# Will this change to a Trainium2 kernel pass its check?

The kernel runs 3 model parts in a row (bertb, ebf, cerebras) on the 8 cores of one Trainium2 chip. It is written with Tile and Bass and kept as a source tree under src/, which a build step joins into one file. The check builds it, runs it in the instruction-level simulator with the race detector on, and compares the outputs with a reference. The source before the change passes.

## The change

~~~diff
--- a/src/bertb/attend.py
+++ b/src/bertb/attend.py
@@ -19,7 +19,7 @@
         nc.tensor.wait_ge(att["mx"], j - 1)
     for b in range(2):
         key = 640 * half + 320 * b
-        op = nc.tensor.matmul(banks[:, b, 0:320], k.t[f"q{head}"][0:64, q : q + m], k.t[f"k{head}"][0:64, key : key + 320], start=True, stop=True)
+        op = nc.tensor.matmul(banks[:, b, 0:320], k.t[f"q{head}"][:, q : q + m], k.t[f"k{head}"][:, key : key + 320], start=True, stop=True)
     op.then_inc(att["sc"], 1)
     nc.vector.wait_ge(att["sc"], j + 1)
     nc.vector.tensor_reduce(k.t["pm"][0:m, j % 8 : j % 8 + 1], banks[:, :, 0:320], AX.XY, ALU.max).then_inc(att["mx"], 1)
@@ -109,7 +109,8 @@
     nc, s = k.nc, k.s
     nc.tensor.wait_ge(s.act, n.act)
     nc.tensor.wait_ge(s.dve, n.dve)
-    nc.tensor.wait_ge(s.pool, n.pool)
+    nc.tensor.wait_ge(s.pool, 12)
+    nc.scalar.preload_act_table_set("natural_log_exp_and_others")
     nc.scalar.wait_ge(s.pe, n.pe)
     nc.vector.wait_ge(s.pe, n.pe)
     nc.vector.memset(k.t["mixa"][:, T:], 0.0)
--- a/src/bertb/ffn.py
+++ b/src/bertb/ffn.py
@@ -12,6 +12,7 @@
     nc, s, t = k.nc, k.s, k.t
     wo = [k.u[f"bertb_wo{h}"] for h in range(2)]
     nc.tensor.wait_ge(s.first["own"], 64)
+    nc.tensor.wait_ge(s.first["rows0"], 32)
     nc.tensor.wait_ge(s.att["mx"], 2 * 16)
     for i in ORDER:
         m = TILES[i][1]
--- a/src/bertb/load.py
+++ b/src/bertb/load.py
@@ -1,23 +1,23 @@
 from concourse import bass
 from src.bertb.config import D, SEG0, SEGS, WIN
 from src.bertb.plan import B_DOWN, B_O
-from src.common import vec
-def rows_act(k):
+def first_act(k):
     nc, s, rows = k.nc, k.s, k.t["rows0"]
+    for i, name in enumerate(("bertb_w_q", "bertb_w_k", "bertb_w_v")):
+        nc.scalar.dma_start(out=k.t["wraw"][:, i], in_=k.ins[name][:, :].rearrange("(k p) n -> p k n", p=128)).then_inc(s.first["wqkv"], 16)
     for i, name in enumerate(("bertb_b_q", "bertb_b_k", "bertb_b_v")):
         nc.scalar.dma_start(out=rows[0:1, 192 * i : 192 * i + 192], in_=bass.AP(k.ins[name], 0, [[192, 1], [1, 192]])).then_inc(s.first["row"], 16)
-    for col, name in ((B_O, "bertb_b_o"), (B_DOWN, "bertb_b_down")):
-        nc.scalar.dma_start(out=rows[0:1, col : col + D], in_=bass.AP(k.ins[name], 0, [[D, 1], [1, D]])).then_inc(s.first["row"], 16)
-    vec.load(nc, s, k.ins, k.t["vec_rows"])
-    for i, name in enumerate(("bertb_g_m", "bertb_b_m")):
-        nc.scalar.dma_start(out=k.t["gm_bm"][:, i, :], in_=bass.AP(k.ins[name], 0, [[0, 120], [1, D]])).then_inc(s.first["bcast"], 16)
 def first_sync(k):
-    nc, s, x = k.nc, k.s, k.ins["bertb_x"]
-    for i, name in enumerate(("bertb_w_q", "bertb_w_k", "bertb_w_v")):
-        nc.sync.dma_start(out=k.t["wraw"][:, i], in_=k.ins[name][:, :].rearrange("(k p) n -> p k n", p=128)).then_inc(s.first["wqkv"], 16)
-    tiles = x[:, :].rearrange("(t p) d -> p t d", p=128)
+    nc, s = k.nc, k.s
+    tiles = k.ins["bertb_x"][:, :].rearrange("(t p) d -> p t d", p=128)
     for i in range(5):
         nc.sync.dma_start(out=k.t["xs"][:, 2 * i : 2 * i + 2, :], in_=tiles[:, 2 * i : 2 * i + 2, :]).then_inc(s.first[f"x{i}"], 16)
+def rows_sync(k):
+    nc, s = k.nc, k.s
+    for col, name in ((B_O, "bertb_b_o"), (B_DOWN, "bertb_b_down")):
+        nc.sync.dma_start(out=k.t["rows0"][0:1, col : col + D], in_=bass.AP(k.ins[name], 0, [[D, 1], [1, D]])).then_inc(s.first["rows0"], 16)
+    for i, name in enumerate(("bertb_g_m", "bertb_b_m")):
+        nc.sync.dma_start(out=k.t["gm_bm"][:, i, :], in_=bass.AP(k.ins[name], 0, [[0, 120], [1, D]])).then_inc(s.first["bcast"], 16)
 def own_sync(k, pid):
     nc, s, x, own, pad = k.nc, k.s, k.ins["bertb_x"], k.t["own"], k.dram["xpad"]
     last = SEG0 + 256 * (SEGS - 1) - 4
--- a/src/bertb/output.py
+++ b/src/bertb/output.py
@@ -8,7 +8,4 @@
         for g in range(3):
             row = 512 + 256 * g + 32 * rank
             to_rank0(out[row : row + 32, :], y0[40 * g + 4 : 40 * g + 36, 1, :], "out0")
-        if rank == 0:
-            k.nc.gpsimd.wait_ge(k.s.rx["out0"], SENDS * sum(exchange.engines(r) for r in range(8)))
-        k.nc.gpsimd.wait_ge(k.s.tx, exchange.ARRIVED + SENDS * exchange.engines(rank))
 
--- a/src/bertb/plan.py
+++ b/src/bertb/plan.py
@@ -10,11 +10,11 @@
         ("xT", [128, 6, PAD], BF16, 15360),
         ("wraw", [128, 3, 6, 192], BF16, 30816),
         ("wab", [128, 3, 6, 128], BF16, 37728),
-        ("ka", [65, T], BF16, 42336),
-        ("kb", [65, T], BF16, 44896),
-        ("qa", [65, T], BF16, 47456),
+        ("ka", [128, T], BF16, 42336),
+        ("kb", [128, T], BF16, 44896),
+        ("qa", [128, T], BF16, 47456),
         ("qbn", [64, PAD], BF16, 50016),
-        ("qb", [65, 8 * HALF], BF16, 52608),
+        ("qb", [128, 8 * HALF], BF16, 52608),
         ("vab", [128, 10, 2, 128], BF16, 54080),
         ("recv", [128, 8, LOC], BF16, 59200),
         ("rows0", [1, 2496], BF16, 62144),
--- a/src/bertb/project.py
+++ b/src/bertb/project.py
@@ -3,27 +3,35 @@
 from src.bertb.plan import AB, RAW
 from src.common.types import ACT, ALU
 CHUNKS = ((0, 512), (512, 512), (1024, 256))
-SELECT = 16
+SELECT = 12
+def frames(k, n):
+    nc, s, t = k.nc, k.s, k.t
+    nc.gpsimd.wait_ge(s.pool, n.pool)
+    for name in ("qa", "ka", "kb", "qb"):
+        nc.gpsimd.memset(t[name][64:128, :], 0.0).then_inc(s.pool, 1)
+    nc.gpsimd.wait_ge(s.pool, n.pool + 4)
+    for head in range(2):
+        nc.gpsimd.memset(t["vab"][:, :, head, HEAD:], 1.0).then_inc(s.pool, 1)
+    nc.gpsimd.wait_ge(s.pool, n.pool + 6)
+    for name in ("ka", "kb"):
+        nc.gpsimd.memset(t[name][64:65, :], 1.0).then_inc(s.pool, 1)
+    return n._replace(pool=n.pool + 8)
 def select(k, n):
     nc, s, t = k.nc, k.s, k.t
     h, not_h = 0, 1
-    nc.vector.memset(t["ka"][64:65, :], 1.0).then_inc(s.dve, 1)
-    nc.vector.memset(t["kb"][64:65, :], 1.0).then_inc(s.dve, 1)
-    for head in range(2):
-        nc.vector.memset(t["vab"][:, :, head, HEAD:], 1.0).then_inc(s.dve, 1)
     raw = t["rows0"][0:1, RAW:AB].rearrange("p (i c) -> p i c", i=3)
     ab = t["rows0"][0:1, AB : AB + 384].rearrange("p (i c) -> p i c", i=3)
     par = t["par"]
     pairs = [(t["wab"][:, i], t["wraw"][:, i], 128) for i in range(3)] + [(ab, raw, 1)]
     nc.vector.wait_ge(s.dve, n.dve)
     nc.vector.wait_ge(s.first["wqkv"], 48)
-    nc.vector.wait_ge(s.first["row"], 80)
+    nc.vector.wait_ge(s.first["row"], 48)
     for out, src, p in pairs:
         nc.vector.tensor_scalar(out[:, :, 0:64], src[:, :, 0:64], par[0:p, not_h : not_h + 1], None, ALU.mult).then_inc(s.dve, 1)
     for out, src, p in pairs:
         nc.vector.tensor_copy(out[:, :, 64:128], src[:, :, 64:128]).then_inc(s.dve, 1)
     for i, (out, src, p) in enumerate(pairs):
-        nc.vector.wait_ge(s.dve, n.dve + 5 + i)
+        nc.vector.wait_ge(s.dve, n.dve + 1 + i)
         nc.vector.scalar_tensor_tensor(out[:, :, 0:64], src[:, :, 128:192], par[0:p, h : h + 1], out[:, :, 0:64], ALU.mult, ALU.add).then_inc(s.dve, 1)
     return n._replace(dve=n.dve + SELECT)
 def transposes(k, n, lo, hi):
@@ -47,7 +55,7 @@
 def groups_before(i):
     return i + 3 * (i // 4)
 def evacs(i):
-    return i // 2 + 1 + 3 * (i // 4)
+    return i // 2 + 1 + 3 * (i // 4) + (SELECT if i % 2 == 0 and i >= 4 else 0)
 def chunk(k, n, c):
     nc, s, t = k.nc, k.s, k.t
     lo, size = CHUNKS[c]
@@ -57,14 +65,14 @@
         g = 3 * c + j
         bank = 4 + g % 4
         pe = n.pe + done + g + 1
-        before = n._replace(act=n.act + done // 2 + g, dve=n.dve + done // 2 + g)
+        before = n._replace(act=n.act + done // 2 + g, dve=n.dve + SELECT + done // 2 + g)
         if j == 0:
             nc.tensor.wait_ge(s.act, before.act)
             nc.tensor.wait_ge(s.dve, before.dve)
         elif g >= 4:
             was = n.act + min(4 * ((g - 4) // 3) + 4, 10) // 2 + g - 3
             nc.tensor.wait_ge(s.act, was)
-            nc.tensor.wait_ge(s.dve, was - n.act + n.dve)
+            nc.tensor.wait_ge(s.dve, was - n.act + n.dve + SELECT)
         if j < 2:
             w = 1 - j
             ps = k.arena.bank(bank, 128, size)
@@ -94,11 +102,12 @@
             nc.scalar.copy(out[64:128], v[64:128]).then_inc(s.act, 1)
 def emit(k, n):
     k.nc.tensor.wait_ge(k.s.pool, 4)
-    k.nc.tensor.wait_ge(k.s.dve, n.dve)
     for c in range(3):
         transposes(k, n, 4 * c, min(4 * c + 4, 10))
+        if c == 0:
+            select(k, n._replace(dve=n.dve + 2))
         chunk(k, n, c)
-    return n._replace(pe=n.pe + 19, act=n.act + 14, dve=n.dve + 14)
+    return n._replace(pe=n.pe + 19, act=n.act + 14, dve=n.dve + 14 + SELECT)
 def half_of_b(k, n):
     nc, s, par = k.nc, k.s, k.t["par"]
     nc.vector.memset(k.t["qbn"][:, T:], 0.0).then_inc(s.dve, 1)
--- a/src/cerebras/output.py
+++ b/src/cerebras/output.py
@@ -1,13 +1,10 @@
 from src.cerebras.config import COLS
 from src.common import exchange
 SENDS = 2
-def send(k, n, sent):
+def send(k, n):
     k.nc.gpsimd.wait_ge(k.s.dve, n.dve)
     k.nc.gpsimd.wait_ge(k.s.act, n.act)
     for rank, to_rank0 in exchange.arms(k):
         for i in range(2):
             to_rank0(k.dram["y2"][128 * i : 128 * i + 128, COLS * rank : COLS * rank + COLS], k.t["y2"][:, i, :], "out2")
-        if rank == 0:
-            k.nc.gpsimd.wait_ge(k.s.rx["out2"], SENDS * sum(exchange.engines(r) for r in range(8)))
-        k.nc.gpsimd.wait_ge(k.s.tx, sent(rank) + SENDS * exchange.engines(rank))
 
--- a/src/cerebras/plan.py
+++ b/src/cerebras/plan.py
@@ -24,7 +24,7 @@
             ("qb_raw", [128, T], BF16, 12448),
             ("qb2", [128, 128], BF16, 12960),
             ("vc", [128, 2, T], BF16, 13216),
-            ("mask", [128, 3, T], BF16, 74048),
+            ("mask", [128, 3, T], BF16, 28320),
             ("prob2", [128, 3, T], BF16, 14240),
             ("prob2T", [128, 3, 2, 128], BF16, 15776),
             ("mix_own", [128, 384], BF16, 17312),
--- a/src/common/consts.py
+++ b/src/common/consts.py
@@ -17,8 +17,9 @@
             ("stat", [128, 32], F32, 3968),
         ],
     )
+def load_id(nc, s, t):
+    nc.sync.dma_start(out=t["pid"][:], in_=bass.AP(nc.partition_id_tensor, 0, [[0, 128], [1, 1]])).then_inc(s.first["pid"], 16)
 def emit(nc, s, n, t):
-    nc.sync.dma_start(out=t["pid"][:], in_=bass.AP(nc.partition_id_tensor, 0, [[0, 128], [1, 1]])).then_inc(s.first["pid"], 16)
     nc.vector.memset(t["vec_rows"][:], 0.0).then_inc(s.dve, 1)
     nc.vector.memset(t["ones"][:], 1.0).then_inc(s.dve, 1)
     nc.vector.memset(t["par"][:, 4:5], -0.5).then_inc(s.dve, 1)
--- a/src/common/exchange.py
+++ b/src/common/exchange.py
@@ -16,6 +16,13 @@
                 out_ap=out, in_ap=in_, remote_sem=k.s.rx[sem], local_sem=k.s.tx, pid=to.pnc, routing_id=to.rid, dma_engine_mask=mask
             )
         yield rank, send
+def finish(k, broadcasts, sends):
+    for arm in k.nc.gpsimd.switch_core_id(n=128):
+        rank = arm.logical % N_CORE
+        if rank == 0:
+            for sem, count in sends:
+                k.nc.gpsimd.wait_ge(k.s.rx[sem], count * sum(engines(r) for r in range(N_CORE)))
+        k.nc.gpsimd.wait_ge(k.s.tx, ARRIVED * broadcasts + engines(rank) * sum(count for _, count in sends))
 def engines(rank):
     return 16 if rank < 4 else 8
 
--- a/src/common/sems.py
+++ b/src/common/sems.py
@@ -12,7 +12,7 @@
     tx: object
 ATT = ("sc", "mx", "nm", "rw", "rc", "st", "ex", "av", "mv")
 RX = ("mix0", "key0", "key1", "val0", "val1", "hand", "mix2", "row2", "stat2", "sum2", "out0", "out1", "out2", "seg2")
-FIRST = ("pid", "wqkv", "x0", "x1", "x2", "x3", "x4", "vec", "row", "xpad", "own", "bcast", "pbpad", "row1", "row2", "vec2", "xs2", "ebf_bias0", "ebf_bias1")
+FIRST = ("pid", "wqkv", "x0", "x1", "x2", "x3", "x4", "vec", "row", "rows0", "xpad", "own", "bcast", "pbpad", "row1", "row2", "vec2", "xs2", "ebf_bias0", "ebf_bias1")
 def alloc(tc):
     new = tc.alloc_semaphore
     return Sems(
--- a/src/common/vec.py
+++ b/src/common/vec.py
@@ -16,11 +16,11 @@
         c += n
     raise KeyError(name)
 def load(nc, s, ins, rows):
-    nc.scalar.wait_ge(s.dve, 1)
+    nc.sync.wait_ge(s.dve, 1)
     for name, n in COLUMNS:
         if name and name not in BY_CORE:
             c = column(name)
-            nc.scalar.dma_start(out=rows[c % 128 : c % 128 + n, c // 128, :], in_=bass.AP(ins[name], 0, [[128, n], [1, 128]])).then_inc(
+            nc.sync.dma_start(out=rows[c % 128 : c % 128 + n, c // 128, :], in_=bass.AP(ins[name], 0, [[128, n], [1, 128]])).then_inc(
                 s.first["vec"], 16
             )
 def transpose(nc, s, n, arena, rows, ident, vec, bank):
--- a/src/ebf/gate.py
+++ b/src/ebf/gate.py
@@ -4,13 +4,13 @@
 from src.common.vec import column
 from src.ebf.config import CH, EPS, LOC
 ORDER = tuple(range(12, 24)) + tuple(range(12))
-SUM_AT, SQ_AT = 18, 24
+SUM_AT = 18
 def up(k, n):
     nc, s, t = k.nc, k.s, k.t
     bias = cols(t["vec"], column("ebf_b_in"), 24)
     for i, h in enumerate(ORDER):
         if i == SUM_AT:
-            sum_channels(k, n, t["uT"], 4, n.act + 12)
+            sum_channels(k, n)
             center(k, n)
         w = k.u[f"ebf_in{h // 6}"]
         if h % 6 == 0:
@@ -25,15 +25,12 @@
         nc.scalar.wait_ge(s.pe, n.pe + i + 1 + (i >= SUM_AT))
         dst = t["uT"][:, h - 12, :] if h >= 12 else t["aT"][:, h, :]
         nc.scalar.activation(out=dst, in_=ps, func=ACT.Gelu_apprx_tanh, bias=bias[h]).then_inc(s.act, 1)
-    nc.tensor.wait_ge(s.dve, n.dve + 3)
-    sum_channels(k, n, t["sq"], 5, 0)
     scale(k, n)
-    return n._replace(pe=n.pe + 26, act=n.act + 24, dve=n.dve + 19, pool=n.pool + 1)
-def sum_channels(k, n, x, bank, act):
-    if act:
-        k.nc.tensor.wait_ge(k.s.act, act)
+    return n._replace(pe=n.pe + 27, act=n.act + 24, dve=n.dve + 20, pool=n.pool + 1)
+def sum_channels(k, n):
+    k.nc.tensor.wait_ge(k.s.act, n.act + 12)
     ones = k.t["ones"][:, 0:128]
-    accumulate(k.nc, k.arena.bank(bank, 128, LOC), [(ones, x[:, c, :]) for c in range(12)]).then_inc(k.s.pe, 1)
+    accumulate(k.nc, k.arena.bank(4, 128, LOC), [(ones, k.t["uT"][:, c, :]) for c in range(12)]).then_inc(k.s.pe, 1)
 def everywhere(stat):
     return stat.unsqueeze(1).broadcast_to([128, 12, LOC])
 def center(k, n):
@@ -46,17 +43,25 @@
     nc.vector.tensor_tensor(t["sq"][:], t["cT"][:], t["cT"][:], ALU.mult).then_inc(s.dve, 1)
 def scale(k, n):
     nc, s, t = k.nc, k.s, k.t
+    nc.tensor.wait_ge(s.dve, n.dve + 3)
+    var = k.arena.bank(5, LOC, 1)
+    accumulate(nc, var, [(t["sq"][:, c, :], t["ones"][:, 0:1]) for c in range(12)]).then_inc(s.pe, 1)
     nc.vector.wait_ge(s.pe, n.pe + 26)
-    nc.vector.tensor_scalar(t["mean_g"][:], k.arena.bank(5, 128, LOC), 1.0 / CH, EPS, ALU.mult, ALU.add).then_inc(s.dve, 1)
+    nc.vector.tensor_scalar(t["var_g"][:, 0:1], var, 1.0 / CH, EPS, ALU.mult, ALU.add).then_inc(s.dve, 1)
     nc.gpsimd.wait_ge(s.dve, n.dve + 4)
-    nc.gpsimd.tensor_tensor(t["rstd_g"][:], t["mean_g"][:], t["par"][:, 4:5].broadcast_to([128, LOC]), ALU.pow).then_inc(s.pool, 1)
+    nc.gpsimd.tensor_tensor(t["var_g"][:, 1:2], t["var_g"][:, 0:1], t["par"][0:LOC, 4:5], ALU.pow).then_inc(s.pool, 1)
     nc.vector.wait_ge(s.pool, n.pool + 1)
-    nc.vector.tensor_tensor(t["cT"][:], t["cT"][:], everywhere(t["rstd_g"][:]), ALU.mult).then_inc(s.dve, 1)
+    nc.vector.tensor_scalar(t["diag_g"][:], t["ident"][0:LOC, 0:LOC], t["var_g"][:, 1:2], None, ALU.mult).then_inc(s.dve, 1)
+    nc.tensor.wait_ge(s.dve, n.dve + 5)
+    rstd = k.arena.bank(4, 128, LOC)
+    accumulate(nc, rstd, [(t["ones_f"][0:LOC, :], t["diag_g"][:])]).then_inc(s.pe, 1)
+    nc.vector.wait_ge(s.pe, n.pe + 27)
+    nc.vector.tensor_tensor(t["cT"][:], t["cT"][:], everywhere(rstd), ALU.mult).then_inc(s.dve, 1)
     gain, bias = cols(t["vec"], column("ebf_g_s"), 12), cols(t["vec"], column("ebf_b_s"), 12)
-    nc.vector.wait_ge(s.dve, n.dve + 5)
+    nc.vector.wait_ge(s.dve, n.dve + 6)
     for c in range(12):
         nc.vector.tensor_scalar(t["uT"][:, c, :], t["cT"][:, c, :], gain[c], bias[c], ALU.mult, ALU.add).then_inc(s.dve, 1)
-    nc.vector.wait_ge(s.dve, n.dve + 17)
+    nc.vector.wait_ge(s.dve, n.dve + 18)
     for side, edge in ((2, slice(0, 4)), (3, slice(LOC - 4, LOC))):
         nc.vector.tensor_scalar(t["uT"][:, :, edge], t["uT"][:, :, edge], t["par"][:, side : side + 1], None, ALU.mult).then_inc(s.dve, 1)
 
--- a/src/ebf/output.py
+++ b/src/ebf/output.py
@@ -1,13 +1,10 @@
 from src.common import exchange
 SENDS = 3
-def send(k, n, sent):
+def send(k, n):
     k.nc.gpsimd.wait_ge(k.s.dve, n.dve)
     k.nc.gpsimd.wait_ge(k.s.act, n.act)
     for rank, to_rank0 in exchange.arms(k):
         for g in range(3):
             row = 256 * g + 32 * rank
             to_rank0(k.dram["y1"][row : row + 32, :], k.t["y1"][32 * g : 32 * g + 32, :], "out1")
-        if rank == 0:
-            k.nc.gpsimd.wait_ge(k.s.rx["out1"], SENDS * sum(exchange.engines(r) for r in range(8)))
-        k.nc.gpsimd.wait_ge(k.s.tx, sent(rank) + SENDS * exchange.engines(rank))
 
--- a/src/ebf/plan.py
+++ b/src/ebf/plan.py
@@ -9,7 +9,7 @@
 PE_VALUES = PE_KEYS + 6
 PE_QUERIES = PE_VALUES + 2
 PE_GATE = PE_QUERIES + 6
-PE_CONV = PE_GATE + 26
+PE_CONV = PE_GATE + 27
 PE_GATE_OUT = PE_CONV + 3
 PE_ATTEND = PE_GATE_OUT + 6
 PE_PROJECT = PE_ATTEND + 2
@@ -34,10 +34,12 @@
             ("cT", [128, 12, LOC], BF16, 15392),
             ("sq", [128, 12, LOC], BF16, 18272),
             ("mean_g", [128, LOC], F32, 21152),
-            ("rstd_g", [128, LOC], F32, 21632),
+            ("var_g", [LOC, 2], F32, 21632),
+            ("diag_g", [LOC, LOC], F32, 27840),
             ("gated", [128, 12, MID], BF16, 22112),
             ("pairT", [128, 12, MID], BF16, 24576),
-            ("mT", [128, 12, OWN], BF16, 27040),
+            ("mT", [128, 12, OWN], BF16, 15392),
+            ("ones_f", [128, 128], F32, 27328),
             ("prob", [128, 2, D], BF16, 29344),
             ("probT", [128, 2, 6, 128], BF16, 32416),
             ("key_all", [128, 8, 6, OWN], BF16, 35648),
@@ -48,15 +50,15 @@
             ("key_own", [128, 6, OWN], BF16, 58496),
             ("value_own", [OWN, D], BF16, 59648),
             ("qT", [128, 6, LOC], BF16, 61184),
-            ("x2", [OWN, D], BF16, 62624),
-            ("xhat2", [OWN, D], BF16, 64160),
-            ("h2T", [128, 6, OWN], BF16, 65696),
-            ("hid1T", [128, 12, OWN], BF16, 66848),
-            ("y1", [OWN, D], BF16, 69152),
-            ("hand_all", [128, 8, 6, 32], BF16, 70688),
-            ("max_sum", [LOC, 24], F32, 73760),
-            ("sel", [LOC, OWN], BF16, 73856),
-            ("ha_own", [128, 6, OWN], BF16, 66848),
+            ("x2", [OWN, D], BF16, 62720),
+            ("xhat2", [OWN, D], BF16, 64256),
+            ("h2T", [128, 6, OWN], BF16, 65792),
+            ("hid1T", [128, 12, OWN], BF16, 66944),
+            ("y1", [OWN, D], BF16, 61184),
+            ("hand_all", [128, 8, 6, 32], BF16, 69248),
+            ("max_sum", [LOC, 24], F32, 27232),
+            ("sel", [LOC, OWN], BF16, 27040),
+            ("ha_own", [128, 6, OWN], BF16, 66944),
             ("xhat3", [32, D], BF16, 54080),
             ("hand_own", [128, 6, 32], BF16, 58496),
         ],
--- a/src/ebf/taps.py
+++ b/src/ebf/taps.py
@@ -12,8 +12,9 @@
     diagonals(k, "dg3", column("ebf_merge_taps"), 3)
     return n._replace(pool=n.pool + 13)
 def select(k, n):
+    k.nc.gpsimd.memset(k.t["ones_f"][:], 1.0).then_inc(k.s.pool, 1)
     k.nc.gpsimd.tensor_copy(k.t["sel"][:].rearrange("p (g q) -> p g q", g=3), own(k.t["ident"][0:LOC, 0:LOC])).then_inc(k.s.pool, 1)
-    return n._replace(pool=n.pool + 1)
+    return n._replace(pool=n.pool + 2)
 def diagonals(k, out, first, taps):
     t, shape = k.t, [128, taps, 128]
     for c in range(12):
--- a/src/schedule.py
+++ b/src/schedule.py
@@ -36,20 +36,22 @@
 def bertb(k, pid):
     nc, s, t = k.nc, k.s, k.t
     n = Counts()
+    consts.load_id(nc, s, t)
+    load.first_act(k)
     load.first_sync(k)
     n = consts.emit(nc, s, n, t)
-    load.rows_act(k)
+    load.rows_sync(k)
     load.own_sync(k, pid)
-    nc.sync.wait_ge(s.dve, 1)
+    vec.load(nc, s, k.ins, t["vec_rows"])
     cer_load.columns(k, pid)
     ebf_load.position_bias(k)
     stream.load(nc, s, [u for u in k.u.values() if u.after <= bertb_plan.PE_OUT])
-    n = project.select(k, n)
+    n = project.frames(k, n)
     n = project.emit(k, n)
     n = project.half_of_b(k, n)
+    n = attend.emit(k, n)
     n = vec.transpose(nc, s, n, k.arena, t["vec_rows"], t["ident"], t["vec"], 0)
     n = taps.gate(k, n)
-    n = attend.emit(k, n)
     n = attend.windows_of_a(k, n)
     nc.gpsimd.wait_ge(s.att["mv"], len(attend.CHUNKS))
     nc.gpsimd.wait_ge(s.pool, n.pool)
@@ -64,14 +66,14 @@
     ffn.up(k, n)
     n = ffn.down(k, before_up)
     n = ffn.norm_m(k, n)
-    output.send(k, n)
+    n = taps.select(k, n)
     return n
 def ebf(k, n, pid):
     n = norm_in.emit(k, n)
-    n = taps.select(k, n)
     n = ebf_project.keys(k, n)
     n = ebf_project.values(k, n)
     ebf_project.send(k, n)
+    output.send(k, n)
     n = ebf_project.queries(k, n)
     n = gate.up(k, n)
     n = conv.taps(k, n)
@@ -86,11 +88,11 @@
     before_up = n
     mlp.up(k, n)
     n = mlp.down(k, before_up)
-    sent = lambda rank: exchange.ARRIVED * 5 + output.SENDS * exchange.engines(rank)
-    ebf_output.send(k, n, sent)
+    n = hand.emit(k, n)
+    ebf_output.send(k, n)
+    return n
+def cerebras(k, n, pid):
     n = cer_load.masks(k, n)
-    return hand.emit(k, n)
-def cerebras(k, n, pid):
     cer_load.residual(k, pid)
     n = cer_project.gains(k, n)
     n = cer_project.emit(k, n)
@@ -100,8 +102,8 @@
     n = cer_mlp.up(k, n)
     n = cer_mlp.down(k, n)
     n = cer_mlp.total(k, n)
-    sent = lambda rank: exchange.ARRIVED * 11 + (output.SENDS + ebf_output.SENDS) * exchange.engines(rank)
-    cer_output.send(k, n, sent)
+    cer_output.send(k, n)
+    exchange.finish(k, 11, (("out0", output.SENDS), ("out1", ebf_output.SENDS), ("out2", cer_output.SENDS)))
 def store(tc, outs, dram):
     nc = tc.nc
     with tc.If(nc.partition_id() == 0):
~~~

## Review

The diff moves vec.transpose after attend.emit in src/schedule.py, swaps n.pool for the constant 12 in src/bertb/attend.py and adds a rows0 wait in src/bertb/ffn.py. Starting from the changed wait on s.pool, what does attend.py wait for, and what do the functions around it read?

~~~text
$ cat -n src/bertb/attend.py | sed -n '60,135p'
60	    if e >= RING:
61	        nc.scalar.wait_ge(att["av"], e - RING + 1)
62	    nc.scalar.activation(out=k.t["pt"][:, e % RING, 0:nq], in_=k.arena.bank(4 + e % 2, 128, nq), func=ACT.Exp).then_inc(att["ex"], 1)
63	def product(k, c, i):
64	    nc, att = k.nc, k.s.att
65	    head, _, nq = CHUNKS[c]
66	    e = N_KEY * c + i
67	    nc.tensor.wait_ge(att["ex"], e + 1)
68	    if i == 0:
69	        nc.tensor.wait_ge(att["mv"], c)
70	    nc.tensor.matmul(
71	        k.arena.bank(7, 128, nq), k.t["vab"][:, i, "ab".index(head), :], k.t["pt"][:, e % RING, 0:nq], start=i == 0, stop=i == N_KEY - 1
72	    ).then_inc(att["av"], 1)
73	def inverse(k, n, c):
74	    nc, s, att, t = k.nc, k.s, k.s.att, k.t
75	    nq = CHUNKS[c][2]
76	    nc.scalar.wait_ge(att["av"], N_KEY * (c + 1))
77	    if c:
78	        nc.scalar.wait_ge(att["mv"], c)
79	    nc.scalar.activation(out=t["rinv"][:, 0:nq], in_=k.arena.bank(7, 64, nq, row0=64), func=ACT.Ln).then_inc(s.act, 1)
80	    nc.scalar.wait_ge(s.act, n.act + 2 * c + 1)
81	    nc.scalar.activation(out=t["rinv"][:, 0:nq], in_=t["rinv"][:, 0:nq], func=ACT.Exp, scale=-1.0).then_inc(s.act, 1)
82	def mix(k, n, c):
83	    nc, s, att, t = k.nc, k.s, k.s.att, k.t
84	    head, q0, nq = CHUNKS[c]
85	    num, rinv = k.arena.bank(7, 64, nq), t["rinv"][:, 0:nq]
86	    nc.vector.wait_ge(s.act, n.act + 2 * c + 2)
87	    if head == "a":
88	        nc.vector.tensor_tensor(t["mixa"][:, q0 : q0 + nq], num, rinv, ALU.mult).then_inc(att["mv"], 1)
89	        return
90	    dve = n.dve + 2 * (c - 3)
91	    for half in range(2):
92	        nc.vector.tensor_scalar(t["kept"][:, half, 0:nq], rinv, t["par"][0:64, 1 - half : 2 - half], None, ALU.mult).then_inc(s.dve, 1)
93	    for half in range(2):
94	        nc.vector.wait_ge(s.dve, dve + 1 + half)
95	        out = t["send"][64:128]
96	        if q0 == 0:
97	            out, by = out[:, :, 32 * half : 32 * half + 32], lambda ap: ap.rearrange("p (r q) -> p r q", r=8)
98	        else:
99	            out = out[:, :, 64:].rearrange("p r (g q) -> p g r q", g=3)[:, :, :, 20 * half : 20 * half + 20]
100	            by = lambda ap: ap.rearrange("p (g r q) -> p g r q", g=3, r=8)
101	        op = nc.vector.tensor_tensor(out, by(num), by(t["kept"][:, half, 0:nq]), ALU.mult)
102	    op.then_inc(att["mv"], 1)
103	def items(c):
104	    out = [(score, c, u, half) for u in range(len(units(c))) for half in range(2)]
105	    for u in range(len(units(c))):
106	        out.insert(min(len(out), 2 * u + 4 + u), (turn, c, u))
107	    return out
108	def emit(k, n):
109	    nc, s = k.nc, k.s
110	    nc.tensor.wait_ge(s.act, n.act)
111	    nc.tensor.wait_ge(s.dve, n.dve)
112	    nc.tensor.wait_ge(s.pool, n.pool)
113	    nc.scalar.wait_ge(s.pe, n.pe)
114	    nc.vector.wait_ge(s.pe, n.pe)
115	    nc.vector.memset(k.t["mixa"][:, T:], 0.0)
116	    def run(item):
117	        f, c, u = item[0], item[1], item[2]
118	        f(k, *item[1:])
119	        if f is score and item[3] == 1:
120	            negate(k, c, u)
121	    for item in items(0):
122	        run(item)
123	    row_copy(k, 0)
124	    for c in range(len(CHUNKS)):
125	        ahead = items(c + 1) if c + 1 < len(CHUNKS) else []
126	        turned(k, c, 0)
127	        turned(k, c, 1)
128	        for i in range(N_KEY):
129	            exponential(k, c, i)
130	            for item in ahead[len(ahead) * i // 9 : len(ahead) * (i + 1) // 9] if i < 9 else []:
131	                run(item)
132	            product(k, c, i)
133	            if i + 2 < N_KEY:
134	                turned(k, c, i + 2)
135	            if i == N_KEY - 2 and ahead:
~~~

Lines 110 to 114 showed attend.emit waiting on s.act, s.dve and s.pool before its tensor work; product reads vab at line 71 and writes bank 7. The diff widens score to every row of the q and k tiles it reads and moves vec.transpose behind this function. Which banks and rows do score, negate, turn and row_copy touch, and on what waits?

~~~text
$ cat -n src/bertb/attend.py | sed -n '1,60p'
1	from src.bertb.config import SEG0, T
2	from src.bertb.project import windows
3	from src.common.types import ACT, ALU, AX
4	CHUNKS = (("a", 0, 256), ("a", 256, 512), ("a", 768, 512), ("b", 256, 480), ("b", 0, 256))
5	N_KEY = T // 128
6	N_UNIT = sum(-(-q // 128) for _, _, q in CHUNKS)
7	RING = 4
8	def units(c):
9	    _, q0, nq = CHUNKS[c]
10	    return [(q0 + u, min(128, nq - u)) for u in range(0, nq, 128)]
11	def unit0(c):
12	    return sum(len(units(i)) for i in range(c))
13	def score(k, c, u, half):
14	    nc, att = k.nc, k.s.att
15	    head, (q, m) = CHUNKS[c][0], units(c)[u]
16	    j = 2 * (unit0(c) + u) + half
17	    banks = k.arena.bank(2 * (j % 2), m, 1024).rearrange("p (b x) -> p b x", b=2)
18	    if j >= 2:
19	        nc.tensor.wait_ge(att["mx"], j - 1)
20	    for b in range(2):
21	        key = 640 * half + 320 * b
22	        op = nc.tensor.matmul(banks[:, b, 0:320], k.t[f"q{head}"][0:64, q : q + m], k.t[f"k{head}"][0:64, key : key + 320], start=True, stop=True)
23	    op.then_inc(att["sc"], 1)
24	    nc.vector.wait_ge(att["sc"], j + 1)
25	    nc.vector.tensor_reduce(k.t["pm"][0:m, j % 8 : j % 8 + 1], banks[:, :, 0:320], AX.XY, ALU.max).then_inc(att["mx"], 1)
26	def negate(k, c, u):
27	    nc, att = k.nc, k.s.att
28	    m, g = units(c)[u][1], unit0(c) + u
29	    nc.vector.wait_ge(att["mx"], 2 * g + 2)
30	    if g >= 4:
31	        nc.vector.wait_ge(att["rw"], g - 3)
32	    nc.vector.tensor_reduce(k.t["nm"][0:m, g % 4 : g % 4 + 1], k.t["pm"][0:m, 2 * g % 8 : 2 * g % 8 + 2], AX.X, ALU.max, negate=True).then_inc(att["nm"], 1)
33	def turn(k, c, u):
34	    nc, att = k.nc, k.s.att
35	    m, g = units(c)[u][1], unit0(c) + u
36	    nc.tensor.wait_ge(att["nm"], g + 1)
37	    if u == 0:
38	        nc.tensor.wait_ge(att["rc"], c)
39	    row = k.arena.bank(6, 1, m, 128 * u, row0=64)
40	    nc.tensor.matmul(row, k.t["nm"][0:m, g % 4 : g % 4 + 1], k.t["ident"][0:m, 0:m], start=True, stop=True).then_inc(att["rw"], 1)
41	def row_copy(k, c):
42	    head, q0, nq = CHUNKS[c]
43	    k.nc.scalar.wait_ge(k.s.att["rw"], unit0(c + 1))
44	    k.nc.scalar.copy(k.t[f"q{head}"][64:65, q0 : q0 + nq], k.arena.bank(6, 1, nq, row0=64)).then_inc(k.s.att["rc"], 1)
45	def turned(k, c, i):
46	    nc, att = k.nc, k.s.att
47	    head, q0, nq = CHUNKS[c]
48	    e = N_KEY * c + i
49	    if i == 0:
50	        nc.tensor.wait_ge(att["rc"], c + 1)
51	    if e >= 2:
52	        nc.tensor.wait_ge(att["ex"], e - 1)
53	    nc.tensor.matmul(
54	        k.arena.bank(4 + e % 2, 128, nq), k.t[f"k{head}"][:, 128 * i : 128 * i + 128], k.t[f"q{head}"][:, q0 : q0 + nq], start=True, stop=True
55	    ).then_inc(att["st"], 1)
56	def exponential(k, c, i):
57	    nc, att = k.nc, k.s.att
58	    nq, e = CHUNKS[c][2], N_KEY * c + i
59	    nc.scalar.wait_ge(att["st"], e + 1)
60	    if e >= RING:
~~~

Score of lines 17 to 25 fills banks 0 to 3, freed by att mx, and row_copy writes row 64 of a q tile after att rw. Since vec.transpose with bank 0 now follows attend.emit in the diff, what does vec.transpose wait for before it writes that bank, and who copies the result out?

~~~text
$ cat -n src/common/vec.py | sed -n '1,45p'
1	from concourse import bass
2	COLUMNS = [
3	    ("bertb_b_up", 24), ("ebf_g_a", 6), ("ebf_b_a", 6), ("ebf_g_g", 6), ("ebf_b_g", 6), ("ebf_b_q", 6), ("ebf_b_k", 6),
4	    ("ebf_b_in", 24), ("ebf_b_o", 6), ("ebf_b_out", 6), ("bertb_g_a", 6), ("bertb_b_a", 6), ("ebf_g_m", 6), ("ebf_b_m", 6), (None, 8),
5	    ("ebf_g_s", 12), ("ebf_b_s", 12), ("ebf_taps", 84), ("ebf_b_mup", 12), (None, 8),
6	    ("ebf_merge_taps", 36), ("cerebras_g_a", 12), ("cerebras_b_a", 12), ("cerebras_g_m", 12), ("cerebras_b_m", 12),
7	    ("cerebras_b_q", 2), ("cerebras_b_k", 2), ("cerebras_b_up", 6), (None, 34),
8	]
9	BY_CORE = ("cerebras_b_q", "cerebras_b_k")
10	N_DMA = sum(name is not None for name, _ in COLUMNS) - len(BY_CORE)
11	def column(name):
12	    c = 0
13	    for other, n in COLUMNS:
14	        if other == name:
15	            return c
16	        c += n
17	    raise KeyError(name)
18	def load(nc, s, ins, rows):
19	    nc.scalar.wait_ge(s.dve, 1)
20	    for name, n in COLUMNS:
21	        if name and name not in BY_CORE:
22	            c = column(name)
23	            nc.scalar.dma_start(out=rows[c % 128 : c % 128 + n, c // 128, :], in_=bass.AP(ins[name], 0, [[128, n], [1, 128]])).then_inc(
24	                s.first["vec"], 16
25	            )
26	def transpose(nc, s, n, arena, rows, ident, vec, bank):
27	    nc.tensor.wait_ge(s.first["vec"], 16 * N_DMA)
28	    nc.tensor.wait_ge(s.first["vec2"], 64)
29	    for i in range(3):
30	        nc.tensor.transpose(arena.bank16(bank, 128, 128, 128 * i), rows[:, i, :], ident[:]).then_inc(s.pe, 1)
31	    nc.vector.wait_ge(s.pe, n.pe + 3)
32	    nc.vector.tensor_copy(vec[:], arena.bank16(bank, 128, 384)).then_inc(s.dve, 1)
33	    return n._replace(pe=n.pe + 3, dve=n.dve + 1)
~~~

Lines 27 to 32 show the PE waiting for vec and vec2 alone, and the vector engine copying bank 0 out under s.dve; bank 0 is free by PE order, since turn waits for nm 16 after mx 32. In the ffn.py hunk the PE waits on own, rows0 and mx: which banks does that function write next, and does it wait for the copy of bank 0?

~~~text
$ cat -n src/bertb/ffn.py | sed -n '1,72p'
1	from src.bertb.config import D, EPS, LOC, TILES
2	from src.bertb.plan import B_DOWN, B_O
3	from src.common import norm, stream, transpose
4	from src.common.types import ACT, ALU
5	from src.common.vec import column
6	ORDER = (1, 0)
7	def pair(k, bank, m):
8	    return k.arena.bank(bank, m, 1024).rearrange("p (b x) -> p b x", b=2)[:, :, 0:384]
9	def halves(ap):
10	    return ap.rearrange("p (b x) -> p b x", b=2)
11	def project(k, n):
12	    nc, s, t = k.nc, k.s, k.t
13	    wo = [k.u[f"bertb_wo{h}"] for h in range(2)]
14	    nc.tensor.wait_ge(s.first["own"], 64)
15	    nc.tensor.wait_ge(s.att["mx"], 2 * 16)
16	    for i in ORDER:
17	        m = TILES[i][1]
18	        for b in range(2):
19	            ps = pair(k, 2 * i, m)[:, b]
20	            nc.tensor.matmul(ps, t["ident"][0:m, 0:m], t["own"][0:m, i, 384 * b : 384 * b + 384], start=True, stop=False)
21	            nc.tensor.matmul(ps, t["ones"][0:1, 0:m], t["rows0"][0:1, B_O + 384 * b : B_O + 384 * b + 384], start=False, stop=False)
22	    for w in wo:
23	        stream.arrived(nc.tensor, s, w)
24	    nc.tensor.wait_ge(s.rx["mix0"], 16)
25	    for i in ORDER:
26	        first, m = TILES[i]
27	        for r in range(8):
28	            for b in range(2):
29	                op = nc.tensor.matmul(
30	                    pair(k, 2 * i, m)[:, b], t["recv"][:, r, first : first + m], wo[r % 2].tensor[:, r // 2, 384 * b : 384 * b + 384], start=False, stop=r == 7
31	                )
32	        op.then_inc(s.pe, 1)
33	    return n._replace(pe=n.pe + 2)
34	def norm_a(k, n):
35	    nc, s, t = k.nc, k.s, k.t
36	    gain = [t["vec"][:, column("bertb_g_a") + c : column("bertb_g_a") + c + 1] for c in range(6)]
37	    bias = [t["vec"][:, column("bertb_b_a") + c : column("bertb_b_a") + c + 1] for c in range(6)]
38	    for o, i in enumerate(ORDER):
39	        m = TILES[i][1]
40	        nc.vector.wait_ge(s.pe, n.pe - 1 + o)
41	        norm.stats(nc, s, n.dve + 3 * o, n.pool + 3 * o, pair(k, 2 * i, m), t["stat"], m, 16 * i, EPS, t["par"])
42	    for o, i in enumerate(ORDER):
43	        m = TILES[i][1]
44	        nc.scalar.wait_ge(s.pool, n.pool + 3 * o + 3)
45	        norm.normalize(nc, s, halves(t["zhat"][0:m, i, :]), pair(k, 2 * i, m), t["stat"], m, 16 * i)
46	    for o, i in enumerate(ORDER):
47	        first, m = TILES[i]
48	        outs = [t["x1T"][:, c, first : first + m] for c in range(6)]
49	        nc.tensor.wait_ge(s.act, n.act + o + 1)
50	        transpose.to_psum(nc, s, k.arena, t["zhat"][:, i, :], t["ident"], m, (4 + 2 * o, 5 + 2 * o))
51	        nc.vector.wait_ge(s.pe, n.pe + 2 * o + 1)
52	        transpose.out_dve(nc, s, k.arena, outs, gain, bias, m, 4 + 2 * o)
53	        nc.scalar.wait_ge(s.pe, n.pe + 2 * o + 2)
54	        transpose.out_act(nc, s, k.arena, outs, gain, bias, m, 5 + 2 * o)
55	    return n._replace(dve=n.dve + 12, pool=n.pool + 6, act=n.act + 8, pe=n.pe + 4)
56	def up(k, n):
57	    nc, s, t = k.nc, k.s, k.t
58	    nc.tensor.wait_ge(s.dve, n.dve)
59	    nc.tensor.wait_ge(s.act, n.act)
60	    for h in range(24):
61	        w = k.u[f"bertb_up{h // 6}"]
62	        if h % 6 == 0:
63	            stream.arrived(nc.tensor, s, w)
64	        if h >= 4:
65	            nc.tensor.wait_ge(s.act, n.act + h - 3)
66	        ps = k.arena.bank(h % 4, 128, LOC)
67	        for c in range(6):
68	            op = nc.tensor.matmul(ps, w.tensor[:, c, 128 * (h % 6) : 128 * (h % 6) + 128], t["x1T"][:, c, :], start=c == 0, stop=c == 5)
69	        op.then_inc(s.pe, 1)
70	        nc.scalar.wait_ge(s.pe, n.pe + h + 1)
71	        bias = t["vec"][:, column("bertb_b_up") + h : column("bertb_b_up") + h + 1]
72	        nc.scalar.activation(out=t["hidT"][:, h, :], in_=ps, func=ACT.Gelu_apprx_tanh, bias=bias).then_inc(s.act, 1)
~~~

Lines 14 to 20 show project waiting for own and mx 32, with rows0 added by the diff, then writing bank 0 when i is 0; no wait there names s.dve, so the copy of vec is an open hazard. What else does schedule.py run between vec.transpose and project?

~~~text
$ cat -n src/schedule.py | sed -n '1,72p'
1	from contextlib import ExitStack
2	from src.bertb import attend, ffn, load, output, project
3	from src.bertb import plan as bertb_plan
4	from src.cerebras import attend as cer_attend
5	from src.cerebras import load as cer_load
6	from src.cerebras import mlp as cer_mlp
7	from src.cerebras import out as cer_out
8	from src.cerebras import output as cer_output
9	from src.cerebras import plan as cer_plan
10	from src.cerebras import project as cer_project
11	from src.common import arena as A
12	from src.common import consts, exchange, sems, stream, vec
13	from src.common.kernel import Kernel
14	from src.common.types import BF16, Counts
15	from src.ebf import attend as ebf_attend
16	from src.ebf import conv, gate, hand, merge, mlp, norm_in, taps
17	from src.ebf import load as ebf_load
18	from src.ebf import output as ebf_output
19	from src.ebf import plan as ebf_plan
20	from src.ebf import project as ebf_project
21	def run(tc, ins, outs):
22	    nc = tc.nc
23	    with ExitStack() as stack:
24	        arena = A.Arena(nc, stack)
25	        t = consts.tensors(arena) | bertb_plan.tensors(arena) | ebf_plan.tensors(arena) | cer_plan.tensors(arena)
26	        shapes = {"y0": [1280, 768], "y1": [768, 768], "y2": [256, 1536], "y1_all": [256, 768], "xpad": [264, 768], "pbpad": [12, ebf_plan.PB]}
27	        dram = {name: nc.dram_tensor(f"{name}_rows", shape, BF16) for name, shape in shapes.items()}
28	        pid = nc.sync.partition_id()
29	        units = stream.place(arena, bertb_plan.units(ins) + ebf_plan.units(ins, dram["pbpad"], pid) + cer_plan.units(ins, pid))
30	        k = Kernel(nc, sems.alloc(tc), t, units, arena, ins, dram)
31	        with tc.tile_critical(name="stack", no_gpsimd_drain=True):
32	            n = bertb(k, pid)
33	            n = ebf(k, n, pid)
34	            cerebras(k, n, pid)
35	        store(tc, outs, dram)
36	def bertb(k, pid):
37	    nc, s, t = k.nc, k.s, k.t
38	    n = Counts()
39	    load.first_sync(k)
40	    n = consts.emit(nc, s, n, t)
41	    load.rows_act(k)
42	    load.own_sync(k, pid)
43	    nc.sync.wait_ge(s.dve, 1)
44	    cer_load.columns(k, pid)
45	    ebf_load.position_bias(k)
46	    stream.load(nc, s, [u for u in k.u.values() if u.after <= bertb_plan.PE_OUT])
47	    n = project.select(k, n)
48	    n = project.emit(k, n)
49	    n = project.half_of_b(k, n)
50	    n = vec.transpose(nc, s, n, k.arena, t["vec_rows"], t["ident"], t["vec"], 0)
51	    n = taps.gate(k, n)
52	    n = attend.emit(k, n)
53	    n = attend.windows_of_a(k, n)
54	    nc.gpsimd.wait_ge(s.att["mv"], len(attend.CHUNKS))
55	    nc.gpsimd.wait_ge(s.pool, n.pool)
56	    exchange.scatter(k, t["recv"][:], t["send"][:].rearrange("p r q -> p (r q)"), "mix0", "R p (S f) -> S p R f")
57	    n = taps.merge(k, n)
58	    n = ffn.project(k, n)
59	    nc.sync.wait_ge(s.pe, n.pe)
60	    ebf_load.rows(k)
61	    stream.load(nc, s, [u for u in k.u.values() if bertb_plan.PE_OUT < u.after <= ebf_plan.PE_CONV])
62	    n = ffn.norm_a(k, n)
63	    before_up = n
64	    ffn.up(k, n)
65	    n = ffn.down(k, before_up)
66	    n = ffn.norm_m(k, n)
67	    output.send(k, n)
68	    return n
69	def ebf(k, n, pid):
70	    n = norm_in.emit(k, n)
71	    n = taps.select(k, n)
72	    n = ebf_project.keys(k, n)
~~~

The hazard between the copy of vec out of bank 0 and the ident matmul into bank 0 in project is still open. The diff keeps windows_of_a between them. Does the rest of attend.py, past line 135, put a wait for s.dve on the tensor engine?

~~~text
$ cat -n src/bertb/attend.py | sed -n '128,180p'
128	        for i in range(N_KEY):
129	            exponential(k, c, i)
130	            for item in ahead[len(ahead) * i // 9 : len(ahead) * (i + 1) // 9] if i < 9 else []:
131	                run(item)
132	            product(k, c, i)
133	            if i + 2 < N_KEY:
134	                turned(k, c, i + 2)
135	            if i == N_KEY - 2 and ahead:
136	                row_copy(k, c + 1)
137	        inverse(k, n, c)
138	        mix(k, n, c)
139	    return n._replace(act=n.act + 2 * len(CHUNKS), dve=n.dve + 4)
140	def windows_of_a(k, n):
141	    nc, s, t = k.nc, k.s, k.t
142	    nc.gpsimd.wait_ge(s.att["mv"], 3)
143	    send = t["send"][0:64]
144	    nc.gpsimd.tensor_copy(send[:, :, 0:64], t["mixa"][:, 0:SEG0].rearrange("p (r q) -> p r q", r=8)).then_inc(s.pool, 1)
145	    segs = windows(t["mixa"], SEG0 - 4, 40).rearrange("p (g r) q -> p g r q", g=3)
146	    nc.gpsimd.tensor_copy(send[:, :, 64:].rearrange("p r (g q) -> p g r q", g=3), segs).then_inc(s.pool, 1)
147	    return n._replace(pool=n.pool + 2)
~~~

Lines 140 to 147 put no tensor-engine wait between vec.transpose and project; in the changed order taps.gate, exchange.scatter and taps.merge stand there too, with their bodies still unread. Project names bank 0 through k.arena.bank in pair, vec.transpose through arena.bank16. How do bank and bank16 map onto PSUM in src, and do other tensor-engine waits on s.dve exist that could lie between?

~~~text
$ grep -rnE 'def bank|def bank16|psum|PSUM|tensor\.wait_ge\(.*s\.dve|^TILES|TILES =|preload_act_table_set|class Arena' src
src/ebf/norm_in.py:13:    transpose.to_psum(nc, s, k.arena, t["xhat"], t["ident"], LOC, (0, 1))
src/ebf/mlp.py:16:    transpose.to_psum(nc, s, k.arena, t["xhat2"], t["ident"], OWN, (0, 1))
src/ebf/mlp.py:27:    nc.tensor.wait_ge(s.dve, n.dve)
src/ebf/project.py:11:    nc.tensor.wait_ge(s.dve, n.dve - 3)
src/ebf/project.py:16:            nc.tensor.wait_ge(s.act if m % 2 else s.dve, (n.act if m % 2 else n.dve) + m // 2)
src/ebf/project.py:33:    nc.tensor.wait_ge(s.dve, n.dve + 1)
src/ebf/project.py:64:            nc.tensor.wait_ge(s.dve, n.dve + m - 1)
src/ebf/merge.py:11:    nc.tensor.wait_ge(s.dve, n.dve)
src/ebf/merge.py:22:    nc.tensor.wait_ge(s.dve, n.dve + 1)
src/ebf/merge.py:26:            nc.tensor.wait_ge(s.act if m % 2 else s.dve, (n.act if m % 2 else n.dve) + m // 2)
src/ebf/merge.py:43:    nc.tensor.wait_ge(s.dve, n.dve)
src/ebf/merge.py:66:            nc.tensor.wait_ge(s.act if c == 4 else s.dve, n.act + 1 if c == 4 else n.dve + 1 + c // 8)
src/ebf/gate.py:21:            nc.tensor.wait_ge(s.dve, n.dve)
src/ebf/gate.py:28:    nc.tensor.wait_ge(s.dve, n.dve + 3)
src/ebf/conv.py:8:    nc.tensor.wait_ge(s.dve, n.dve)
src/ebf/conv.py:13:            nc.tensor.wait_ge(s.dve, n.dve + 1)
src/ebf/conv.py:30:    nc.tensor.wait_ge(s.dve, n.dve)
src/ebf/conv.py:34:            nc.tensor.wait_ge(s.act if m % 2 else s.dve, (n.act if m % 2 else n.dve) + m // 2 - 1)
src/ebf/attend.py:59:    nc.tensor.wait_ge(s.dve, n.dve)
src/common/transpose.py:2:def to_psum(nc, s, arena, x, ident, m, banks):
src/common/arena.py:12:class Arena:
src/common/arena.py:16:        self.psum = nc.alloc_psum_tensor("psum", [128, 8 * BANK], F32)
src/common/arena.py:17:        self.psum16 = self.psum[:].bitcast(BF16)
src/common/arena.py:21:    def bank(self, b, rows, cols, lo=0, row0=0):
src/common/arena.py:22:        return self.psum[row0 : row0 + rows, b * BANK + lo : b * BANK + lo + cols]
src/common/arena.py:23:    def bank16(self, b, rows, cols, lo=0):
src/common/arena.py:24:        return self.psum16[0:rows, 2 * b * BANK + lo : 2 * b * BANK + lo + cols]
src/cerebras/mlp.py:23:    nc.tensor.wait_ge(s.dve, n.dve + 4)
src/cerebras/mlp.py:43:    nc.tensor.wait_ge(s.dve, n.dve)
src/cerebras/mlp.py:80:    nc.tensor.wait_ge(s.dve, n.dve)
src/cerebras/project.py:28:    nc.tensor.wait_ge(s.dve, n.dve)
src/cerebras/attend.py:5:TILES = ((0, 0), (0, 1), (1, 0))
src/cerebras/attend.py:9:    nc.tensor.wait_ge(s.dve, n.dve)
src/cerebras/attend.py:23:        nc.tensor.wait_ge(s.dve, n.dve + 5 + 2 * u)
src/cerebras/attend.py:30:        nc.tensor.wait_ge(s.dve, n.dve + 10 + u)
src/bertb/config.py:12:TILES = ((0, 64), (64, 120))
src/bertb/project.py:35:            nc.tensor.wait_ge(s.act if i % 2 else s.dve, (n.act if i % 2 else n.dve) + evacs(i - 4))
src/bertb/project.py:63:            nc.tensor.wait_ge(s.dve, before.dve)
src/bertb/project.py:67:            nc.tensor.wait_ge(s.dve, was - n.act + n.dve)
src/bertb/project.py:97:    k.nc.tensor.wait_ge(k.s.dve, n.dve)
(43 lines in all)
~~~

Lines 16 to 24 of arena.py place bank and bank16 in one PSUM tensor, so both views of bank 0 share bytes; the printed matches show no tensor-engine wait on s.dve in bertb/attend.py or vec.py, but three of 43 lines were cut. The diff also moves select between transposes and chunk: can its waits or the SELECT counts of evacs block or meet other increments?

~~~text
$ cat -n src/bertb/project.py | sed -n '28,107p'
28	    return n._replace(dve=n.dve + SELECT)
29	def transposes(k, n, lo, hi):
30	    nc, s, t = k.nc, k.s, k.t
31	    for i in range(lo, hi):
32	        bank = i % 4
33	        nc.tensor.wait_ge(s.first[f"x{i // 2}"], 16)
34	        if i >= 4:
35	            nc.tensor.wait_ge(s.act if i % 2 else s.dve, (n.act if i % 2 else n.dve) + evacs(i - 4))
36	        for c in range(6):
37	            op = nc.tensor.transpose(k.arena.bank16(bank, 128, 128, 128 * c), t["xs"][:, i, 128 * c : 128 * c + 128], t["ident"][:])
38	        op.then_inc(s.pe, 1)
39	        src = k.arena.bank16(bank, 128, 768).rearrange("p (c q) -> p c q", c=6)
40	        dst = t["xT"][:, :, 128 * i : 128 * i + 128]
41	        if i % 2:
42	            nc.scalar.wait_ge(s.pe, n.pe + groups_before(i) + 1)
43	            nc.scalar.copy(dst, src).then_inc(s.act, 1)
44	        else:
45	            nc.vector.wait_ge(s.pe, n.pe + groups_before(i) + 1)
46	            nc.vector.tensor_copy(dst, src).then_inc(s.dve, 1)
47	def groups_before(i):
48	    return i + 3 * (i // 4)
49	def evacs(i):
50	    return i // 2 + 1 + 3 * (i // 4)
51	def chunk(k, n, c):
52	    nc, s, t = k.nc, k.s, k.t
53	    lo, size = CHUNKS[c]
54	    tiles = size // 128
55	    done = min(4 * c + 4, 10)
56	    for j in range(3):
57	        g = 3 * c + j
58	        bank = 4 + g % 4
59	        pe = n.pe + done + g + 1
60	        before = n._replace(act=n.act + done // 2 + g, dve=n.dve + done // 2 + g)
61	        if j == 0:
62	            nc.tensor.wait_ge(s.act, before.act)
63	            nc.tensor.wait_ge(s.dve, before.dve)
64	        elif g >= 4:
65	            was = n.act + min(4 * ((g - 4) // 3) + 4, 10) // 2 + g - 3
66	            nc.tensor.wait_ge(s.act, was)
67	            nc.tensor.wait_ge(s.dve, was - n.act + n.dve)
68	        if j < 2:
69	            w = 1 - j
70	            ps = k.arena.bank(bank, 128, size)
71	            for c6 in range(6):
72	                nc.tensor.matmul(ps, t["wab"][:, w, c6, :], t["xT"][:, c6, lo : lo + size], start=c6 == 0, stop=False)
73	            nc.tensor.matmul(ps, t["rows0"][0:1, AB + 128 * w : AB + 128 * w + 128], t["ones"][0:1, 0:size], start=False, stop=True).then_inc(s.pe, 1)
74	        else:
75	            for i in range(tiles):
76	                ps = k.arena.bank(bank, 128, 128, 128 * i)
77	                for c6 in range(6):
78	                    nc.tensor.matmul(ps, t["xT"][:, c6, lo + 128 * i : lo + 128 * i + 128], t["wab"][:, 2, c6, :], start=c6 == 0, stop=False)
79	                op = nc.tensor.matmul(ps, t["ones"][0:1, 0:128], t["rows0"][0:1, AB + 256 : AB + 384], start=False, stop=True)
80	            op.then_inc(s.pe, 1)
81	        nc.vector.wait_ge(s.pe, pe)
82	        nc.scalar.wait_ge(s.pe, pe)
83	        a, b = k.arena.bank(bank, 64, size), k.arena.bank(bank, 64, size, row0=64)
84	        if j == 0:
85	            nc.vector.tensor_copy(t["ka"][0:64, lo : lo + size], a).then_inc(s.dve, 1)
86	            nc.scalar.copy(t["kb"][0:64, lo : lo + size], b).then_inc(s.act, 1)
87	        elif j == 1:
88	            nc.vector.tensor_scalar(t["qa"][0:64, lo : lo + size], a, 0.125, None, ALU.mult).then_inc(s.dve, 1)
89	            nc.scalar.activation(out=t["qbn"][:, lo : lo + size], in_=b, func=ACT.Copy, scale=0.125).then_inc(s.act, 1)
90	        else:
91	            v = k.arena.bank(bank, 128, 128 * tiles).rearrange("p (i h c) -> p i h c", i=tiles, h=2)
92	            out = t["vab"][:, 4 * c : 4 * c + tiles, :, 0:HEAD]
93	            nc.vector.tensor_copy(out[0:64], v[0:64]).then_inc(s.dve, 1)
94	            nc.scalar.copy(out[64:128], v[64:128]).then_inc(s.act, 1)
95	def emit(k, n):
96	    k.nc.tensor.wait_ge(k.s.pool, 4)
97	    k.nc.tensor.wait_ge(k.s.dve, n.dve)
98	    for c in range(3):
99	        transposes(k, n, 4 * c, min(4 * c + 4, 10))
100	        chunk(k, n, c)
101	    return n._replace(pe=n.pe + 19, act=n.act + 14, dve=n.dve + 14)
102	def half_of_b(k, n):
103	    nc, s, par = k.nc, k.s, k.t["par"]
104	    nc.vector.memset(k.t["qbn"][:, T:], 0.0).then_inc(s.dve, 1)
105	    nc.vector.wait_ge(s.act, n.act)
106	    nc.vector.wait_ge(s.dve, n.dve + 1)
107	    out = k.t["qb"][0:64, :]
~~~

With SELECT 12, chunk 0 waits for n.dve + 14, which is two copies plus 12 increments, and line 35 reaches back to evacs(0) to evacs(5), so those DVE counts fit the order. The copy of bank 0 is still open. taps.gate and taps.merge stand between vec.transpose and project: do they put anything on the tensor engine, and what do they wait for?

~~~text
$ cat -n src/ebf/taps.py | sed -n '1,40p'
1	from src.common.types import ALU
2	from src.common.vec import column
3	from src.ebf.config import LOC, own
4	def gate(k, n):
5	    k.nc.gpsimd.wait_ge(k.s.dve, n.dve)
6	    diagonals(k, "dg7", column("ebf_taps"), 7)
7	    return n._replace(pool=n.pool + 12)
8	def merge(k, n):
9	    mid = k.t["vec"][:, column("ebf_merge_taps") + 12 : column("ebf_merge_taps") + 24]
10	    k.nc.gpsimd.tensor_scalar(mid, mid, 1.0, None, ALU.add).then_inc(k.s.pool, 1)
11	    k.nc.gpsimd.wait_ge(k.s.pool, n.pool + 1)
12	    diagonals(k, "dg3", column("ebf_merge_taps"), 3)
13	    return n._replace(pool=n.pool + 13)
14	def select(k, n):
15	    k.nc.gpsimd.tensor_copy(k.t["sel"][:].rearrange("p (g q) -> p g q", g=3), own(k.t["ident"][0:LOC, 0:LOC])).then_inc(k.s.pool, 1)
16	    return n._replace(pool=n.pool + 1)
17	def diagonals(k, out, first, taps):
18	    t, shape = k.t, [128, taps, 128]
19	    for c in range(12):
20	        tap = t["vec"][:, first + c : first + c + 12 * (taps - 1) + 1 : 12]
21	        eye = t["ident"][:].unsqueeze(1).broadcast_to(shape)
22	        k.nc.gpsimd.tensor_tensor(t[out][:, c], eye, tap.unsqueeze(2).broadcast_to(shape), ALU.mult).then_inc(k.s.pool, 1)
~~~

exchange.scatter also stands between vec.transpose and project in schedule.py line 56, and the diff adds finish to src/common/exchange.py. Does scatter issue anything on the tensor engine?

~~~text
$ cat -n src/common/exchange.py | sed -n '1,60p'
1	from concourse import replica_groups as groups
2	N_CORE = 8
3	ARRIVED = 16
4	def scatter(k, out, in_, sem, pattern):
5	    k.nc.gpsimd.remote_dma_broadcast_einops(out, in_, remote_sem=k.s.rx[sem], local_sem=k.s.tx, rearrange=pattern)
6	def gather(k, out, in_, sem, pattern, **sizes):
7	    k.nc.gpsimd.remote_dma_broadcast_einops(out, in_, remote_sem=k.s.rx[sem], local_sem=k.s.tx, repeat=pattern, sizes=sizes or None)
8	def arms(k):
9	    for arm in k.nc.gpsimd.switch_core_id(n=128):
10	        rank = arm.logical % N_CORE
11	        phys = groups.logical_to_physical_core_id(arm.logical - rank)
12	        to = type(arm.pa).from_phys(phys)
13	        mask = groups.get_dma_mask_from_physical(arm.pa.phys, phys)
14	        def send(out, in_, sem):
15	            k.nc.gpsimd.remote_dma(
16	                out_ap=out, in_ap=in_, remote_sem=k.s.rx[sem], local_sem=k.s.tx, pid=to.pnc, routing_id=to.rid, dma_engine_mask=mask
17	            )
18	        yield rank, send
19	def engines(rank):
20	    return 16 if rank < 4 else 8
~~~

src/bertb/load.py loads own, the diff adds loads there under the new rows0 semaphore, and project waits on both before bank 0. Which queue increments own, and does anything in that chain of loads come after the copy of vec on the vector engine?

~~~text
$ cat -n src/bertb/load.py | sed -n '1,45p'
1	from concourse import bass
2	from src.bertb.config import D, SEG0, SEGS, WIN
3	from src.bertb.plan import B_DOWN, B_O
4	from src.common import vec
5	def rows_act(k):
6	    nc, s, rows = k.nc, k.s, k.t["rows0"]
7	    for i, name in enumerate(("bertb_b_q", "bertb_b_k", "bertb_b_v")):
8	        nc.scalar.dma_start(out=rows[0:1, 192 * i : 192 * i + 192], in_=bass.AP(k.ins[name], 0, [[192, 1], [1, 192]])).then_inc(s.first["row"], 16)
9	    for col, name in ((B_O, "bertb_b_o"), (B_DOWN, "bertb_b_down")):
10	        nc.scalar.dma_start(out=rows[0:1, col : col + D], in_=bass.AP(k.ins[name], 0, [[D, 1], [1, D]])).then_inc(s.first["row"], 16)
11	    vec.load(nc, s, k.ins, k.t["vec_rows"])
12	    for i, name in enumerate(("bertb_g_m", "bertb_b_m")):
13	        nc.scalar.dma_start(out=k.t["gm_bm"][:, i, :], in_=bass.AP(k.ins[name], 0, [[0, 120], [1, D]])).then_inc(s.first["bcast"], 16)
14	def first_sync(k):
15	    nc, s, x = k.nc, k.s, k.ins["bertb_x"]
16	    for i, name in enumerate(("bertb_w_q", "bertb_w_k", "bertb_w_v")):
17	        nc.sync.dma_start(out=k.t["wraw"][:, i], in_=k.ins[name][:, :].rearrange("(k p) n -> p k n", p=128)).then_inc(s.first["wqkv"], 16)
18	    tiles = x[:, :].rearrange("(t p) d -> p t d", p=128)
19	    for i in range(5):
20	        nc.sync.dma_start(out=k.t["xs"][:, 2 * i : 2 * i + 2, :], in_=tiles[:, 2 * i : 2 * i + 2, :]).then_inc(s.first[f"x{i}"], 16)
21	def own_sync(k, pid):
22	    nc, s, x, own, pad = k.nc, k.s, k.ins["bertb_x"], k.t["own"], k.dram["xpad"]
23	    last = SEG0 + 256 * (SEGS - 1) - 4
24	    nc.sync.dma_start(out=pad[0:260, :], in_=x[last : last + 260, :]).then_inc(s.first["xpad"], 16)
25	    nc.sync.dma_start(out=pad[260:264, :], in_=x[0:4, :]).then_inc(s.first["xpad"], 16)
26	    nc.sync.dma_start(out=own[0:64, 0, :], in_=x[bass.ds(pid * 64, 64), :]).then_inc(s.first["own"], 16)
27	    for g in range(2):
28	        nc.sync.dma_start(out=own[WIN * g : WIN * g + WIN, 1, :], in_=x[bass.ds(pid * 32 + (SEG0 + 256 * g - 4), WIN), :]).then_inc(s.first["own"], 16)
29	    nc.sync.wait_ge(s.first["xpad"], 32)
30	    nc.sync.dma_start(out=own[2 * WIN : 3 * WIN, 1, :], in_=pad[bass.ds(pid * 32, WIN), :]).then_inc(s.first["own"], 16)
~~~

Lines 26 to 30 feed own from the sync queue with no wait on s.dve; taps and scatter run on gpsimd only as printed, so neither orders bank 0. The attend hunk also adds preload_act_table_set with a set name, absent from the printed src matches. Does lib/concourse define that call and that set name, or would the build refuse it?

~~~text
$ grep -rnE 'def preload_act_table_set|natural_log_exp_and_others' lib/concourse
(library or docs, not printed)
~~~

The grep pointed to bass_core_rust.pyi line 488, which declares preload_act_table_set with a set name, and to act_sets.py lines 205 and 530, which list natural_log_exp_and_others, so no unknown name is likely refused. What does the check report for the unordered accesses to PSUM bank 0, left between the copy in vec.py line 32 and the matmul in ffn.py line 20?

## Verdict

1. The change moves vec.transpose from before attend.emit to after it. It writes PSUM bank 0 on the PE (vec.py 30), and the vector engine copies it to vec (line 32).
2. Before, attend.py 111 made the PE wait for s.dve at n.dve, which counted that copy, before any score wrote bank 0.
3. Now that wait comes ahead of the transposes. The next PE code is ffn.project: lines 14 and 15 wait for own and mx 32, and the diff adds rows0. Own and rows0 come from sync-queue loads; mx 32 precedes turn's nm 16, hence also the transposes. None follows the copy.
4. Between them, windows_of_a, scatter and the taps functions issue gpsimd instructions. The mix0 wait at ffn.py 24 comes after the ident matmul of line 20.
5. With i = 0 that matmul writes bank 0, rows 0 to 63. arena.py 16 to 24 puts bank and bank16 in one PSUM tensor, so it hits the bytes still being copied. The vector engine is likely still in mix then.
6. Closed: the scores' use of bank 0 (nm 16), the SELECT counts of project.py (n.dve + 14 at chunk 0), row_copy against the wider scores (att rw, separate columns), the table-set name.
7. Open: the moved ebf and cerebras tiles, and the y0 send delayed without a wait on tx; their lifetimes were not read. The bank 0 hazard weighs most.

Forecast: data race.

## The check

~~~text
tile_stack_bertb_ebf_cerebras.py: 41 modules, 1854 lines
E   concourse.bass_interp.WorkerRaceCondition: Worker process crashed during simulation: 1 (exit code 1), 2 (exit code 1), 3 (exit code 1), 4 (exit code 1), 5 (exit code 1), 6 (exit code 1), 7 (exit code 1), 8 (exit code 1)
E   Worker 1 raised bass_rust.PsumBankConflict: PSUM bank conflict (core 0): DVE READ(psum) and the earlier PE WRITE(psum) both use PSUM bank 0, partitions 0-31, and nothing orders them: the earlier instruction is PE instruction #360 and engine DVE is only synchronized with PE instructions through #355. Two engines may not access one 2048-byte PSUM bank within the same 32-partition quadrant at the same time, reads included and whether or not their bytes overlap (here partitions 0-63 on PE and 0-127 on DVE): the bank is one single-ported RAM per partition and the hardware does not arbitrate. On trn2 the NEFF runs to completion and NRT reports TRAINIUM_NC_ERROR_TYPE_PSUM_COLLISION (NRT_EXEC_COMPLETED_WITH_ERR, code 1004), a colliding read can return corrupted data and a colliding Activation or DVE write is mostly dropped; measured for every pairing of a PE write, an Activation read or write and a DVE read or write in one block, clean across quadrants and across banks. Order the two with a semaphore wait, or put them on different banks. (neuron-cc's scheduler fences such pairs, in a pas
E   Prior Instruction I-1332 :  PE Matmult out=[dt.float32@psum_set:[[4096, 64], [1, 384]]] in=[dt.bfloat16@timed_kernel/own_116_set:[[1536, 64], [1, 384]], dt.bfloat16@timed_kernel/ident_94_set:[[128, 64], [1, 64]]] start_tensor_calc=True stop_tensor_calc=False tile_size=(64, 64) tile_position=(0, 0)  layer=timed_kernel
E   Current Instruction I-1291 : DVE TensorCopy wait:S[pe]>=22 out=[dt.float32@timed_kernel/vec_97_set:[[384, 128], [1, 384]]] in=[dt.bfloat16@psum_set:[[8192, 128], [1, 384]]]  update:S[dve]++1 layer=timed_kernel
E   Prior WRITE AP: PhysicalAccessPattern(ap=[[4096, 64], [1, 384]], offset=0, dtype=dt.float32, dynamic_ap_info=None, memref='psum', memsetref='psum_set', shape_register=None, bass_ap=None)
E   Current READ AP: PhysicalAccessPattern(ap=[[8192, 128], [1, 384]], offset=0, dtype=dt.bfloat16, dynamic_ap_info=None, memref='psum', memsetref='psum_set', shape_register=None, bass_ap=None)
E   Prior Instruction Traceback:
E     File "test_sim_stack_bertb_ebf_cerebras.py", line 1161, in test_tile_stack_bertb_ebf_cerebras
E       _rtest()
E     File "test_sim_stack_bertb_ebf_cerebras.py", line 867, in test_tile_stack_bertb_ebf_cerebras
E       _ret = tile_stack_bertb_ebf_cerebras_kernel(tc, ins, outs)
E     File "src/main.py:15, in tile_stack_bertb_ebf_cerebras_kernel
E       schedule__run(tc, ins, outs)
E     File "src/schedule.py:32, in schedule__run
E       n = schedule__bertb(k, pid)
E     File "src/schedule.py:60, in schedule__bertb
E       n = bertb_ffn__project(k, n)
E     File "src/bertb/ffn.py:21, in bertb_ffn__project
E       nc.tensor.matmul(ps, t["ident"][0:m, 0:m], t["own"][0:m, i, 384 * b : 384 * b + 384], start=True, stop=False)
E   Current Instruction Traceback:
E     File "test_sim_stack_bertb_ebf_cerebras.py", line 1161, in test_tile_stack_bertb_ebf_cerebras
E       _rtest()
E     File "test_sim_stack_bertb_ebf_cerebras.py", line 867, in test_tile_stack_bertb_ebf_cerebras
E       _ret = tile_stack_bertb_ebf_cerebras_kernel(tc, ins, outs)
E     File "src/main.py:15, in tile_stack_bertb_ebf_cerebras_kernel
E       schedule__run(tc, ins, outs)
E     File "src/schedule.py:32, in schedule__run
E       n = schedule__bertb(k, pid)
E     File "src/schedule.py:53, in schedule__bertb
E       n = common_vec__transpose(nc, s, n, k.arena, t["vec_rows"], t["ident"], t["vec"], 0)
E     File "src/common/vec.py:32, in common_vec__transpose
E       nc.vector.tensor_copy(vec[:], arena.bank16(bank, 128, 384)).then_inc(s.dve, 1)
E   (The other workers' errors are in this exception's `raised`, and on stderr.)
1 failed
~~~

## Finding the cause

The check named PSUM bank 0: the PE matmul of ffn.py line 21 precedes the vector copy of vec.py line 32 with nothing to order them. A PE wait for s.dve in ffn.project needs n.dve to count that copy exactly. Does half_of_b return a count that matches its increments, ahead of attend.emit and vec.transpose?

~~~text
$ cat -n src/bertb/project.py | sed -n '103,135p'
103	def emit(k, n):
104	    k.nc.tensor.wait_ge(k.s.pool, 4)
105	    for c in range(3):
106	        transposes(k, n, 4 * c, min(4 * c + 4, 10))
107	        if c == 0:
108	            select(k, n._replace(dve=n.dve + 2))
109	        chunk(k, n, c)
110	    return n._replace(pe=n.pe + 19, act=n.act + 14, dve=n.dve + 14 + SELECT)
111	def half_of_b(k, n):
112	    nc, s, par = k.nc, k.s, k.t["par"]
113	    nc.vector.memset(k.t["qbn"][:, T:], 0.0).then_inc(s.dve, 1)
114	    nc.vector.wait_ge(s.act, n.act)
115	    nc.vector.wait_ge(s.dve, n.dve + 1)
116	    out = k.t["qb"][0:64, :]
117	    tokens = k.t["qbn"][:, 0:SEG0].rearrange("p (r q) -> p r q", r=8)
118	    parts = (
119	        (out[:, 0:256].rearrange("p (r q) -> p r q", r=8), lambda half: tokens[:, :, 32 * half : 32 * half + 32]),
120	        (out[:, 256:].rearrange("p (w q) -> p w q", w=24), lambda half: windows(k.t["qbn"], SEG0 - 4 + 20 * half, 20)),
121	    )
122	    for dst, src in parts:
123	        nc.vector.tensor_scalar(dst, src(0), par[0:64, 1:2], None, ALU.mult).then_inc(s.dve, 1)
124	    for i, (dst, src) in enumerate(parts):
125	        nc.vector.wait_ge(s.dve, n.dve + 2 + i)
126	        nc.vector.scalar_tensor_tensor(dst, src(1), par[0:64, 0:1], dst, ALU.mult, ALU.add).then_inc(s.dve, 1)
127	    return n._replace(dve=n.dve + 5)
128	def windows(tensor, first, width):
129	    rows, cols = tensor.shape
130	    return bass.AP(tensor, first, [[cols, rows], [32, 24], [1, width]])
~~~

half_of_b increments s.dve five times and returns n.dve + 5 (lines 113 to 127), attend.emit returns n.dve + 4 and vec.transpose n.dve + 1, so n.dve at ffn.project includes the copy of bank 0. Does a tensor-engine wait for that count clear the conflict, and does the check then pass?

The check reports PsumBankConflict on bank 0: the vector engine's TensorCopy of vec.py line 32 against the earlier PE Matmult of ffn.py line 21, which reads own and ident. The src/schedule.py hunk that puts vec.transpose after attend.emit set it off. Before, the PE wait for s.dve at n.dve in attend.emit (attend.py line 111) counted that copy before any score wrote bank 0. Now that wait precedes the transposes. After them, project waits for own, rows0 and mx 32, and none of these follows the copy, so the PE writes tile 0 into bank 0 while the copy waits behind the last mix on the vector engine. At project, n.dve already includes the copy's increment.

~~~diff
--- a/src/bertb/ffn.py
+++ b/src/bertb/ffn.py
@@ -14,6 +14,7 @@
     nc.tensor.wait_ge(s.first["own"], 64)
     nc.tensor.wait_ge(s.first["rows0"], 32)
     nc.tensor.wait_ge(s.att["mx"], 2 * 16)
+    nc.tensor.wait_ge(s.dve, n.dve)
     for i in ORDER:
         m = TILES[i][1]
         for b in range(2):
~~~

The conflict on bank 0 should be gone, because the PE waits for the vector copy before project writes. The copy needs PE transposes that come earlier, so no cycle is expected. The check likely passes; the moved ebf tiles and the delayed y0 send remain unread risks.

~~~text
tile_stack_bertb_ebf_cerebras.py: 41 modules, 1855 lines
E   concourse.bass_interp.WorkerRaceCondition: Worker process crashed during simulation: 1 (exit code 1), 2 (exit code 1), 3 (exit code 1), 4 (exit code 1), 5 (exit code 1), 6 (exit code 1), 7 (exit code 1), 8 (exit code 1)
E   Worker 1 raised bass_rust.RaceCondition: Single-core race (core 0)
E   WRITE(timed_kernel/hand_own_166) without proper synchronization with prior op READ(timed_kernel/key_own_153) that updates tx to 32, but this WRITE only waited on tx >= 0. The prior op reads the source of core 0's remote-DMA group 1: 6 of 8 directions arrived; core 0 semaphore 143: arrival value 2, this WRITE is ordered after 16; core 3 semaphore 143: arrival value 14, this WRITE is ordered after 0; core 6 semaphore 143: arrival value 14, this WRITE is ordered after 0; core 4 semaphore 143: arrival value 14, this WRITE is ordered after 0; core 1 semaphore 143: arrival value 14, this WRITE is ordered after 0; core 2 semaphore 143: arrival value 14, this WRITE is ordered after 0 (semaphore values counted in increments since the start of the program).
E   Prior Instruction I-2004 :  PL RemoteDMABroadcastHostgenTriggerAnt wait:S[act]>=64 out=[dt.bfloat16@timed_kernel/key_all_148_set:[[4608, 128], [576, 8], [1, 288]]] in=[dt.bfloat16@timed_kernel/key_own_153_set:[[576, 128], [1, 288]]] contiguous_bytes=576 remote_sem=143 remote_sem_name=rx_key0 local_sem_update=SyncUpdate(sync_type='semaphore', id=156, ant_name='tx', update_mode='sem-add-imm', update_value=16, update_reg=None) src_stride_d=0 src_stride_i=262144 src_stride_j=0 dst_stride_s=1152 dst_stride_i=262144 dst_stride_j=0 dim_i=128 dim_j=1 dst_shared=False cce=0 cce_dtype=0 replica_group_size=8 port_peer_only=False  layer=timed_kernel
E   Current Instruction I-3933 : DVE TensorCopy wait:S[pe]>=139 out=[dt.bfloat16@timed_kernel/hand_own_166_set:[[192, 128], [1, 192]]] in=[dt.bfloat16@psum_set:[[8192, 128], [1, 192]]]  update:S[dve]++1 layer=timed_kernel
E   Prior READ AP: PhysicalAccessPattern(ap=[[576, 128], [1, 288]], offset=0, dtype=dt.bfloat16, dynamic_ap_info=None, memref='timed_kernel/key_own_153', memsetref='timed_kernel/key_own_153_set', shape_register=None, bass_ap=None)
E   Current WRITE AP: PhysicalAccessPattern(ap=[[192, 128], [1, 192]], offset=0, dtype=dt.bfloat16, dynamic_ap_info=None, memref='timed_kernel/hand_own_166', memsetref='timed_kernel/hand_own_166_set', shape_register=None, bass_ap=None)
E   Shadow view of prior READ:1154
E   Shadow view of current WRITE:2234
E   Prior Instruction Traceback:
E     File "test_sim_stack_bertb_ebf_cerebras.py", line 1161, in test_tile_stack_bertb_ebf_cerebras
E       _rtest()
E     File "test_sim_stack_bertb_ebf_cerebras.py", line 867, in test_tile_stack_bertb_ebf_cerebras
E       _ret = tile_stack_bertb_ebf_cerebras_kernel(tc, ins, outs)
E     File "src/main.py:15, in tile_stack_bertb_ebf_cerebras_kernel
E       schedule__run(tc, ins, outs)
E     File "src/schedule.py:33, in schedule__run
E       n = schedule__ebf(k, n, pid)
E     File "src/schedule.py:75, in schedule__ebf
E       ebf_project__send(k, n)
E     File "src/ebf/project.py:51, in ebf_project__send
E       common_exchange__gather(k, to, mine, f"key{i}", "R p f -> S p R f")
E     File "src/common/exchange.py:7, in common_exchange__gather
E       k.nc.gpsimd.remote_dma_broadcast_einops(out, in_, remote_sem=k.s.rx[sem], local_sem=k.s.tx, repeat=pattern, sizes=sizes or None)
E     File "concourse/bass.py", line 830, in remote_dma_broadcast_einops
E   Current Instruction Traceback:
E     File "test_sim_stack_bertb_ebf_cerebras.py", line 1161, in test_tile_stack_bertb_ebf_cerebras
E       _rtest()
E     File "test_sim_stack_bertb_ebf_cerebras.py", line 867, in test_tile_stack_bertb_ebf_cerebras
E       _ret = tile_stack_bertb_ebf_cerebras_kernel(tc, ins, outs)
E     File "src/main.py:15, in tile_stack_bertb_ebf_cerebras_kernel
E       schedule__run(tc, ins, outs)
E     File "src/schedule.py:33, in schedule__run
E       n = schedule__ebf(k, n, pid)
E     File "src/schedule.py:91, in schedule__ebf
E       n = ebf_hand__emit(k, n)
E     File "src/ebf/hand.py:20, in ebf_hand__emit
E       nc.vector.tensor_copy(t["hand_own"][:].rearrange("p c q -> p (c q)"), k.arena.bank16(0, 128, 6 * m)).then_inc(s.dve, 1)
E   caused by RuntimeError: in instruction I-3933: OpDebugInfo(OpDebugInfoData { op_name: None, tensorizer_id: None, filename: Some("tile_stack_bertb_ebf_cerebras.py"), lineno: Some(1452), bass_funcname: Some("ebf_hand__emit"), kernel_name: Some("test_tile_stack_bertb_ebf_cerebras:timed_kernel"), 
E   (The other workers' errors are in this exception's `raised`, and on stderr.)
1 failed
~~~

The new output names hand_own's write at hand.py line 20 against the gather's read of key_own, and the change took the tx wait out of all three output sends. ebf/plan.py puts both tiles at 58496. What does hand.emit wait for before line 20, and how did the removed tx wait reach the vector engine?

~~~text
$ cat -n src/ebf/hand.py | sed -n '1,45p'
1	from src.common import exchange, norm
2	from src.common.mm import halves
3	from src.ebf.config import EPS
4	def emit(k, n):
5	    nc, s, t = k.nc, k.s, k.t
6	    m, x = 32, t["y1"][0:32, :]
7	    nc.gpsimd.wait_ge(s.dve, n.dve)
8	    nc.gpsimd.wait_ge(s.act, n.act)
9	    exchange.gather(k, k.dram["y1_all"][:, :], x, "seg2", "R p f -> S (R p) f")
10	    nc.vector.wait_ge(s.dve, n.dve)
11	    nc.vector.wait_ge(s.act, n.act)
12	    norm.stats(nc, s, n.dve, n.pool, halves(x), t["stat"], m, 0, EPS, t["par"])
13	    nc.scalar.wait_ge(s.pool, n.pool + 3)
14	    norm.normalize(nc, s, t["xhat3"][:], x, t["stat"], m, 0)
15	    nc.tensor.wait_ge(s.act, n.act + 1)
16	    for c in range(6):
17	        op = nc.tensor.transpose(k.arena.bank16(0, 128, m, m * c), t["xhat3"][:, 128 * c : 128 * c + 128], t["ident"][0:m, 0:m])
18	    op.then_inc(s.pe, 1)
19	    nc.vector.wait_ge(s.pe, n.pe + 1)
20	    nc.vector.tensor_copy(t["hand_own"][:].rearrange("p c q -> p (c q)"), k.arena.bank16(0, 128, 6 * m)).then_inc(s.dve, 1)
21	    nc.gpsimd.wait_ge(s.dve, n.dve + 4)
22	    exchange.gather(k, t["hand_all"][:].rearrange("p r c q -> p r (c q)"), t["hand_own"][:].rearrange("p c q -> p (c q)"), "hand", "R p f -> S p R f")
23	    return n._replace(dve=n.dve + 4, pool=n.pool + 3, act=n.act + 1, pe=n.pe + 1)
~~~

The message names the source of one remote send as overwritten; other sources may be reused too. Which tiles does ebf/plan.py place beside 58496, 59648 and 61184?

~~~text
$ cat -n src/ebf/plan.py | sed -n '1,80p'
1	from concourse import bass
2	from src.bertb import plan as before
3	from src.common import arena as A
4	from src.common.stream import Unit, by_chunks
5	from src.common.types import BF16, F32
6	from src.ebf.config import D, LOC, MID, OWN
7	PE_NORM = before.PE_END
8	PE_KEYS = PE_NORM + 2
9	PE_VALUES = PE_KEYS + 6
10	PE_QUERIES = PE_VALUES + 2
11	PE_GATE = PE_QUERIES + 6
12	PE_CONV = PE_GATE + 27
13	PE_GATE_OUT = PE_CONV + 3
14	PE_ATTEND = PE_GATE_OUT + 6
15	PE_PROJECT = PE_ATTEND + 2
16	PE_MERGE = PE_PROJECT + 8
17	PE_NORM_M = PE_MERGE + 4
18	PE_UP = PE_NORM_M + 2
19	PE_DOWN = PE_UP + 12
20	PE_HAND = PE_DOWN + 1
21	PE_END = PE_HAND + 1
22	B_V, B_MERGE, B_DOWN = 0, 768, 1536
23	PB = 1552
24	def tensors(arena):
25	    diagonals = A.table(arena, A.DIAG, A.WORK, [("dg7", [128, 12, 7, 128], BF16, 0), ("dg3", [128, 12, 3, 128], BF16, 21504)])
26	    return diagonals | A.table(
27	        arena, A.WORK, A.END,
28	        [
29	            ("rows1", [1, 2304], BF16, 0),
30	            ("mixn", [128, D], BF16, 4608),
31	            ("mixT1", [128, 6, LOC], BF16, 6144),
32	            ("aT", [128, 12, LOC], BF16, 9632),
33	            ("uT", [128, 12, LOC], BF16, 12512),
34	            ("cT", [128, 12, LOC], BF16, 15392),
35	            ("sq", [128, 12, LOC], BF16, 18272),
36	            ("mean_g", [128, LOC], F32, 21152),
37	            ("var_g", [LOC, 2], F32, 21632),
38	            ("diag_g", [LOC, LOC], F32, 27840),
39	            ("gated", [128, 12, MID], BF16, 22112),
40	            ("pairT", [128, 12, MID], BF16, 24576),
41	            ("mT", [128, 12, OWN], BF16, 15392),
42	            ("ones_f", [128, 128], F32, 27328),
43	            ("prob", [128, 2, D], BF16, 29344),
44	            ("probT", [128, 2, 6, 128], BF16, 32416),
45	            ("key_all", [128, 8, 6, OWN], BF16, 35648),
46	            ("value_all", [128, 6, D], BF16, 44864),
47	            ("xhat", [LOC, D], BF16, 54080),
48	            ("haT", [128, 6, LOC], BF16, 55616),
49	            ("hgT", [128, 6, LOC], BF16, 57056),
50	            ("key_own", [128, 6, OWN], BF16, 58496),
51	            ("value_own", [OWN, D], BF16, 59648),
52	            ("qT", [128, 6, LOC], BF16, 61184),
53	            ("x2", [OWN, D], BF16, 62720),
54	            ("xhat2", [OWN, D], BF16, 64256),
55	            ("h2T", [128, 6, OWN], BF16, 65792),
56	            ("hid1T", [128, 12, OWN], BF16, 66944),
57	            ("y1", [OWN, D], BF16, 61184),
58	            ("hand_all", [128, 8, 6, 32], BF16, 69248),
59	            ("max_sum", [LOC, 24], F32, 27232),
60	            ("sel", [LOC, OWN], BF16, 27040),
61	            ("ha_own", [128, 6, OWN], BF16, 66944),
62	            ("xhat3", [32, D], BF16, 54080),
63	            ("hand_own", [128, 6, 32], BF16, 58496),
64	        ],
65	    )
66	def units(ins, pbpad, pid):
67	    w = lambda name, c0, c1: ins[f"ebf_w_{name}"][:, c0:c1].rearrange("(k p) n -> p k n", p=128)
68	    rows = lambda name, r0, r1: ins[f"ebf_w_{name}"][r0:r1, :].rearrange("(k p) n -> p k n", p=128)
69	    out = [
70	        Unit("ebf_k", [128, 6, D], by_chunks(w("k", 0, D), 3), PE_VALUES),
71	        Unit("ebf_v", [128, 6, D], by_chunks(w("v", 0, D), 3), PE_QUERIES),
72	        Unit("ebf_q", [128, 6, D], by_chunks(w("q", 0, D), 3), PE_GATE),
73	    ]
74	    for b, done in ((2, 6), (3, 12), (0, 18), (1, 25)):
75	        out.append(Unit(f"ebf_in{b}", [128, 6, D], by_chunks(w("in", D * b, D * b + D), 3), PE_GATE + done))
76	    for b in range(2):
77	        out.append(Unit(f"ebf_out{b}", [128, 6, D], by_chunks(rows("out", D * b, D * b + D), 3), PE_ATTEND))
78	    for b in range(2):
79	        window = lambda q: bass.AP(pbpad, pid * -32 + (736 - 256 * (2 - q) + 6 * b * PB), [[1, 40], [PB, 6], [1, D]])
80	        parts = [(slice(40 * q, 40 * q + 40), window(q)) for q in range(3)]
~~~

The gather that reads key_own is in ebf/project.py send. Which tiles do its gathers read, and how many broadcasts does it count on tx?

~~~text
$ cat -n src/ebf/project.py | sed -n '1,75p'
1	from src.common import exchange, stream
2	from src.common.mm import accumulate, cols, pair
3	from src.common.types import ACT, ALU
4	from src.common.vec import column
5	from src.ebf.config import D, LOC, OWN, own
6	from src.ebf.plan import B_V
7	def keys(k, n):
8	    nc, s, t = k.nc, k.s, k.t
9	    w = k.u["ebf_k"]
10	    stream.arrived(nc.tensor, s, w)
11	    nc.tensor.wait_ge(s.dve, n.dve - 3)
12	    nc.tensor.wait_ge(s.act, n.act - 3)
13	    bias = cols(t["vec"], column("ebf_b_k"), 6)
14	    for m in range(6):
15	        if m >= 2:
16	            nc.tensor.wait_ge(s.act if m % 2 else s.dve, (n.act if m % 2 else n.dve) + m // 2)
17	        ps = k.arena.bank(2 + m % 2, 128, LOC)
18	        accumulate(nc, ps, [(w.tensor[:, c, 128 * m : 128 * m + 128], t["haT"][:, c, :]) for c in range(6)]).then_inc(s.pe, 1)
19	        dst = t["key_own"][:, m, :].rearrange("p (g q) -> p g q", g=3)
20	        if m % 2:
21	            nc.scalar.wait_ge(s.pe, n.pe + m + 1)
22	            nc.scalar.activation(out=dst, in_=own(ps), func=ACT.Identity, bias=bias[m]).then_inc(s.act, 1)
23	        else:
24	            nc.vector.wait_ge(s.pe, n.pe + m + 1)
25	            nc.vector.tensor_scalar(dst, own(ps), bias[m], None, ALU.add).then_inc(s.dve, 1)
26	    return n._replace(pe=n.pe + 6, dve=n.dve + 3, act=n.act + 3)
27	def values(k, n):
28	    nc, s, t = k.nc, k.s, k.t
29	    w = k.u["ebf_v"]
30	    stream.arrived(nc.tensor, s, w)
31	    nc.tensor.wait_ge(s.first["row1"], 48)
32	    nc.vector.tensor_copy(t["ha_own"][:].rearrange("p c (g q) -> p c g q", g=3), t["haT"][:].rearrange("p c (g q) -> p c g q", g=3)[:, :, :, 4:36]).then_inc(s.dve, 1)
33	    nc.tensor.wait_ge(s.dve, n.dve + 1)
34	    for b in range(2):
35	        ps = pair(k.arena, 4, OWN)[:, b]
36	        part = slice(384 * b, 384 * b + 384)
37	        accumulate(nc, ps, [(t["ones"][0:1, 0:OWN], t["rows1"][0:1, B_V + 384 * b : B_V + 384 * b + 384])], stop=False)
38	        accumulate(nc, ps, [(t["ha_own"][:, c, :], w.tensor[:, c, part]) for c in range(6)], start=False).then_inc(s.pe, 1)
39	    nc.vector.wait_ge(s.pe, n.pe + 1)
40	    nc.vector.tensor_copy(t["value_own"][:, 0:384], pair(k.arena, 4, OWN)[:, 0]).then_inc(s.dve, 1)
41	    nc.scalar.wait_ge(s.pe, n.pe + 2)
42	    nc.scalar.copy(t["value_own"][:, 384:], pair(k.arena, 4, OWN)[:, 1]).then_inc(s.act, 1)
43	    return n._replace(pe=n.pe + 2, dve=n.dve + 2, act=n.act + 1)
44	def send(k, n):
45	    nc, s, t = k.nc, k.s, k.t
46	    for i in range(2):
47	        nc.gpsimd.wait_ge(s.dve, n.dve - 3 + i)
48	        nc.gpsimd.wait_ge(s.act, n.act - 3 + 2 * i)
49	        part = slice(3 * i, 3 * i + 3)
50	        to, mine = t["key_all"][:, :, part].rearrange("p r m q -> p r (m q)"), t["key_own"][:, part].rearrange("p m q -> p (m q)")
51	        exchange.gather(k, to, mine, f"key{i}", "R p f -> S p R f")
52	    nc.gpsimd.wait_ge(s.dve, n.dve)
53	    nc.gpsimd.wait_ge(s.act, n.act)
54	    for i in range(2):
55	        part = slice(384 * i, 384 * i + 384)
56	        exchange.gather(k, t["value_all"][:, :, part], t["value_own"][:, part], f"val{i}", "R (g i) f -> S (R i) g f", g=6)
57	def queries(k, n):
58	    nc, s, t = k.nc, k.s, k.t
59	    w = k.u["ebf_q"]
60	    stream.arrived(nc.tensor, s, w)
61	    bias = cols(t["vec"], column("ebf_b_q"), 6)
62	    for m in range(6):
63	        if m >= 2:
64	            nc.tensor.wait_ge(s.dve, n.dve + m - 1)
65	        ps = k.arena.bank(6 + m % 2, 128, LOC)
66	        accumulate(nc, ps, [(w.tensor[:, c, 128 * m : 128 * m + 128], t["haT"][:, c, :]) for c in range(6)]).then_inc(s.pe, 1)
67	        nc.vector.wait_ge(s.pe, n.pe + m + 1)
68	        nc.vector.tensor_scalar(t["qT"][:, m, :], ps, bias[m], 0.125, ALU.add, ALU.mult).then_inc(s.dve, 1)
69	    return n._replace(pe=n.pe + 6, dve=n.dve + 6)
~~~

The removed waits counted one, five and eleven broadcasts on tx. Which calls of scatter, gather and the sends raise tx, and which lines wait on tx or rx in src now?

~~~text
$ grep -rnE 's\.tx|exchange\.(scatter|gather|arms|finish|ARRIVED)|\.rx\[|to_rank0\(' src
src/ebf/output.py:6:    for rank, to_rank0 in exchange.arms(k):
src/ebf/output.py:9:            to_rank0(k.dram["y1"][row : row + 32, :], k.t["y1"][32 * g : 32 * g + 32, :], "out1")
src/ebf/hand.py:9:    exchange.gather(k, k.dram["y1_all"][:, :], x, "seg2", "R p f -> S (R p) f")
src/ebf/hand.py:22:    exchange.gather(k, t["hand_all"][:].rearrange("p r c q -> p r (c q)"), t["hand_own"][:].rearrange("p c q -> p (c q)"), "hand", "R p f -> S p R f")
src/ebf/project.py:51:        exchange.gather(k, to, mine, f"key{i}", "R p f -> S p R f")
src/ebf/project.py:56:        exchange.gather(k, t["value_all"][:, :, part], t["value_own"][:, part], f"val{i}", "R (g i) f -> S (R i) g f", g=6)
src/ebf/attend.py:22:        nc.tensor.wait_ge(s.rx[f"key{h // 6}"], 16)
src/ebf/attend.py:53:        nc.tensor.wait_ge(s.rx[f"val{h // 6}"], 16)
src/schedule.py:58:    exchange.scatter(k, t["recv"][:], t["send"][:].rearrange("p r q -> p (r q)"), "mix0", "R p (S f) -> S p R f")
src/schedule.py:106:    exchange.finish(k, 11, (("out0", output.SENDS), ("out1", ebf_output.SENDS), ("out2", cer_output.SENDS)))
src/common/exchange.py:5:    k.nc.gpsimd.remote_dma_broadcast_einops(out, in_, remote_sem=k.s.rx[sem], local_sem=k.s.tx, rearrange=pattern)
src/common/exchange.py:7:    k.nc.gpsimd.remote_dma_broadcast_einops(out, in_, remote_sem=k.s.rx[sem], local_sem=k.s.tx, repeat=pattern, sizes=sizes or None)
src/common/exchange.py:16:                out_ap=out, in_ap=in_, remote_sem=k.s.rx[sem], local_sem=k.s.tx, pid=to.pnc, routing_id=to.rid, dma_engine_mask=mask
src/common/exchange.py:24:                k.nc.gpsimd.wait_ge(k.s.rx[sem], count * sum(engines(r) for r in range(N_CORE)))
src/common/exchange.py:25:        k.nc.gpsimd.wait_ge(k.s.tx, ARRIVED * broadcasts + engines(rank) * sum(count for _, count in sends))
src/cerebras/output.py:7:    for rank, to_rank0 in exchange.arms(k):
src/cerebras/output.py:9:            to_rank0(k.dram["y2"][128 * i : 128 * i + 128, COLS * rank : COLS * rank + COLS], k.t["y2"][:, i, :], "out2")
src/cerebras/mlp.py:11:    nc.vector.wait_ge(s.rx["stat2"], 16)
src/cerebras/mlp.py:16:    nc.vector.wait_ge(s.rx["row2"], 16)
src/cerebras/mlp.py:75:    exchange.scatter(k, t["sum_all"][:].rearrange("p r (i c) -> p r i c", i=2), t["part"][:], "sum2", "R p i (S c) -> S p R i c")
src/cerebras/mlp.py:85:    nc.tensor.wait_ge(s.rx["sum2"], 16)
src/cerebras/project.py:10:    nc.vector.wait_ge(s.rx["hand"], 16)
src/cerebras/project.py:11:    nc.scalar.wait_ge(s.rx["hand"], 16)
src/cerebras/attend.py:37:    exchange.gather(k, t["mix_all"][:], t["mix_own"][:], "mix2", "R p f -> S p R f")
src/cerebras/load.py:32:    k.nc.sync.wait_ge(k.s.rx["seg2"], 16)
src/cerebras/out.py:13:    nc.tensor.wait_ge(s.rx["mix2"], 16)
src/cerebras/out.py:24:    exchange.gather(k, t["stat_all"][:].rearrange("p r i c -> p r (i c)"), t["stat_own"][:].rearrange("p i c -> p (i c)"), "stat2", "R p f -> S p R f")
src/cerebras/out.py:26:    exchange.gather(k, t["row_all"][:].rearrange("p r i c -> p r (i c)"), t["row_own"][:].rearrange("p i c -> p (i c)"), "row2", "R p f -> S p R f")
src/bertb/output.py:6:    for rank, to_rank0 in exchange.arms(k):
src/bertb/output.py:7:        to_rank0(out[64 * rank : 64 * rank + 64, :], y0[0:64, 0, :], "out0")
src/bertb/output.py:10:            to_rank0(out[row : row + 32, :], y0[40 * g + 4 : 40 * g + 36, 1, :], "out0")
src/bertb/ffn.py:26:    nc.tensor.wait_ge(s.rx["mix0"], 16)
~~~

The order of the two sends, hand.emit and the masks in the changed schedule decides where a tx wait can stand. In which order do the ebf and cerebras steps now run?

~~~text
$ cat -n src/schedule.py | sed -n '52,118p'
52	    n = attend.emit(k, n)
53	    n = vec.transpose(nc, s, n, k.arena, t["vec_rows"], t["ident"], t["vec"], 0)
54	    n = taps.gate(k, n)
55	    n = attend.windows_of_a(k, n)
56	    nc.gpsimd.wait_ge(s.att["mv"], len(attend.CHUNKS))
57	    nc.gpsimd.wait_ge(s.pool, n.pool)
58	    exchange.scatter(k, t["recv"][:], t["send"][:].rearrange("p r q -> p (r q)"), "mix0", "R p (S f) -> S p R f")
59	    n = taps.merge(k, n)
60	    n = ffn.project(k, n)
61	    nc.sync.wait_ge(s.pe, n.pe)
62	    ebf_load.rows(k)
63	    stream.load(nc, s, [u for u in k.u.values() if bertb_plan.PE_OUT < u.after <= ebf_plan.PE_CONV])
64	    n = ffn.norm_a(k, n)
65	    before_up = n
66	    ffn.up(k, n)
67	    n = ffn.down(k, before_up)
68	    n = ffn.norm_m(k, n)
69	    n = taps.select(k, n)
70	    return n
71	def ebf(k, n, pid):
72	    n = norm_in.emit(k, n)
73	    n = ebf_project.keys(k, n)
74	    n = ebf_project.values(k, n)
75	    ebf_project.send(k, n)
76	    output.send(k, n)
77	    n = ebf_project.queries(k, n)
78	    n = gate.up(k, n)
79	    n = conv.taps(k, n)
80	    k.nc.sync.wait_ge(k.s.dve, n.dve)
81	    cer_load.rows(k, pid)
82	    stream.load(k.nc, k.s, [u for u in k.u.values() if u.after > ebf_plan.PE_CONV])
83	    n = conv.project(k, n)
84	    n = ebf_attend.emit(k, n)
85	    n = merge.project(k, n)
86	    n = merge.emit(k, n)
87	    n = mlp.norm_m(k, n)
88	    before_up = n
89	    mlp.up(k, n)
90	    n = mlp.down(k, before_up)
91	    n = hand.emit(k, n)
92	    ebf_output.send(k, n)
93	    return n
94	def cerebras(k, n, pid):
95	    n = cer_load.masks(k, n)
96	    cer_load.residual(k, pid)
97	    n = cer_project.gains(k, n)
98	    n = cer_project.emit(k, n)
99	    n = cer_attend.emit(k, n)
100	    n = cer_out.emit(k, n)
101	    n = cer_mlp.norm_m(k, n)
102	    n = cer_mlp.up(k, n)
103	    n = cer_mlp.down(k, n)
104	    n = cer_mlp.total(k, n)
105	    cer_output.send(k, n)
106	    exchange.finish(k, 11, (("out0", output.SENDS), ("out1", ebf_output.SENDS), ("out2", cer_output.SENDS)))
107	def store(tc, outs, dram):
108	    nc = tc.nc
109	    with tc.If(nc.partition_id() == 0):
110	        nc.sync.dma_start(out=outs[0][:, :], in_=dram["y0"][:, :])
111	        nc.sync.dma_start(out=outs[1][:, :], in_=dram["y1"][:, :])
112	        nc.sync.dma_start(out=outs[2][:, :], in_=dram["y2"][:, :])
~~~

The wait removed from ebf_output.send held gpsimd until tx counted five broadcasts and the out0 and out1 sends. No tx wait runs ahead of hand.emit now, so key_own at 58496, value_own at 59648, y0 and y1 may be reused while they are being sent. Which cerebras tiles does cerebras/plan.py put over y1 at 61184 and over hand_own at 58496?

~~~text
$ cat -n src/cerebras/plan.py | sed -n '1,66p'
1	from concourse import bass
2	from src.common import arena as A
3	from src.common.stream import Unit, by_chunks
4	from src.common.types import BF16, F32
5	from src.cerebras.config import COLS, D, HID, T
6	from src.ebf import plan as before
7	PE_PROJECT = before.PE_END
8	PE_ATTEND = PE_PROJECT + 6
9	PE_OUT = PE_ATTEND + 9
10	PE_NORM = PE_OUT + 2
11	PE_UP = PE_NORM + 4
12	PE_DOWN = PE_UP + 6
13	PE_SUM = PE_DOWN + 8
14	PE_END = PE_SUM + 1
15	B_V, B_O, B_DOWN = 0, 256, 448
16	def tensors(arena):
17	    return A.table(
18	        arena, A.WORK, A.END,
19	        [
20	            ("hT", [128, 12, T], BF16, 0),
21	            ("rows2", [1, 640], BF16, 9632),
22	            ("kc", [128, 2, T], BF16, 10912),
23	            ("qa2", [128, T], BF16, 11936),
24	            ("qb_raw", [128, T], BF16, 12448),
25	            ("qb2", [128, 128], BF16, 12960),
26	            ("vc", [128, 2, T], BF16, 13216),
27	            ("mask", [128, 3, T], BF16, 28320),
28	            ("prob2", [128, 3, T], BF16, 14240),
29	            ("prob2T", [128, 3, 2, 128], BF16, 15776),
30	            ("mix_own", [128, 384], BF16, 17312),
31	            ("xs2", [128, 2, COLS], BF16, 18080),
32	            ("row_own", [128, 2, COLS], BF16, 18848),
33	            ("stat_own", [128, 2, 6], F32, 19616),
34	            ("soft", [128, 8], F32, 19680),
35	            ("mix_all", [128, 8, 384], BF16, 19712),
36	            ("row_all", [128, 8, 2, COLS], BF16, 25856),
37	            ("stat_all", [128, 8, 2, 6], F32, 32000),
38	            ("xhat4", [128, 2, D], BF16, 32416),
39	            ("h4T", [128, 12, T], BF16, 38560),
40	            ("hid4T", [128, 6, T], BF16, 44704),
41	            ("part", [128, 2, D], BF16, 47776),
42	            ("sum_all", [128, 8, 2 * COLS], BF16, 53920),
43	            ("y2", [128, 2, COLS], BF16, 60064),
44	        ],
45	    )
46	def units(ins, pid):
47	    heads = slice(None)
48	    out = []
49	    for i, name in enumerate("kqv"):
50	        w = ins[f"cerebras_w_{name}"]
51	        a = w[:, bass.ds(pid % 2 * 256, 128)].rearrange("(k p) n -> p k n", p=128)
52	        b = w[:, 128:256].rearrange("(k p) n -> p k n", p=128)
53	        out.append(Unit(f"cerebras_{name}", [128, 12, 256], [((heads, heads, slice(0, 128)), a), ((heads, heads, slice(128, 256)), b)], PE_PROJECT + 2 * i + 2))
54	    rows = lambda name: ins[f"cerebras_w_{name}"][:, :].rearrange("(k p) n -> p k n", p=128)
55	    out.append(Unit("cerebras_o", [128, 12, COLS], by_chunks(rows("o"), 6), PE_NORM))
56	    for b in range(2):
57	        out.append(Unit(f"cerebras_up{b}", [128, 6, HID], by_chunks(rows("up")[:, 6 * b : 6 * b + 6], 3), PE_DOWN))
58	    for b in range(2):
59	        out.append(Unit(f"cerebras_down{b}", [128, 6, 768], by_chunks(rows("down")[:, :, 768 * b : 768 * b + 768], 3), PE_DOWN + 4 * b + 4))
60	    return out
~~~

y0 is now sent by output.send after ebf_project.send, and the tx wait that guarded its source is gone. Where does bertb/plan.py place y0 and send, and which ebf tiles printed above lie over them?

~~~text
$ cat -n src/bertb/plan.py | sed -n '1,60p'
1	from concourse import bass
2	from src.bertb.config import D, HALF, LOC, T
3	from src.common import arena as A
4	from src.common.stream import Unit, by_chunks
5	from src.common.types import BF16, F32
6	PAD = T + 8
7	def tensors(arena):
8	    first = [
9	        ("xs", [128, 10, D], BF16, 0),
10	        ("xT", [128, 6, PAD], BF16, 15360),
11	        ("wraw", [128, 3, 6, 192], BF16, 30816),
12	        ("wab", [128, 3, 6, 128], BF16, 37728),
13	        ("ka", [128, T], BF16, 42336),
14	        ("kb", [128, T], BF16, 44896),
15	        ("qa", [128, T], BF16, 47456),
16	        ("qbn", [64, PAD], BF16, 50016),
17	        ("qb", [128, 8 * HALF], BF16, 52608),
18	        ("vab", [128, 10, 2, 128], BF16, 54080),
19	        ("recv", [128, 8, LOC], BF16, 59200),
20	        ("rows0", [1, 2496], BF16, 62144),
21	        ("own", [120, 2, D], BF16, 67136),
22	        ("gm_bm", [120, 2, D], BF16, 70208),
23	        ("pm", [128, 8], F32, 73280),
24	        ("nm", [128, 16], BF16, 73312),
25	        ("y0", [120, 2, D], BF16, 73568),
26	    ]
27	    over_xs = [
28	        ("pt", [128, 4, 512], BF16, 0),
29	        ("mixa", [64, PAD], BF16, 4096),
30	        ("send", [128, 8, LOC], BF16, 6688),
31	        ("rinv", [64, 512], F32, 9632),
32	        ("kept", [64, 2, 480], F32, 11680),
33	    ]
34	    ffn = [
35	        ("zhat", [120, 2, D], BF16, 15360),
36	        ("x1T", [128, 6, LOC], BF16, 18432),
37	        ("hidT", [128, 24, LOC], BF16, 20640),
38	        ("tmp", [120, 2, D], F32, 29472),
39	    ]
40	    return A.table(arena, A.WORK, A.END, first + over_xs + ffn)
41	PE_PROJECT, PE_VEC, PE_OUT, PE_NORM, PE_UP, PE_DOWN, PE_END = 0, 19, 22, 24, 28, 52, 57
42	ATT = {"sc": 32, "mx": 32, "nm": 16, "rw": 16, "rc": 5, "st": 50, "ex": 50, "av": 50, "mv": 5}
43	RAW, AB, B_O, B_DOWN = 0, 576, 960, 1728
44	def units(ins):
45	    wo, up, down = ins["bertb_w_o"], ins["bertb_w_up"], ins["bertb_w_down"]
46	    lo, hi = slice(0, 64), slice(64, 128)
47	    out = []
48	    for h in range(2):
49	        a = bass.AP(wo, 128 * h * D, [[D, 64], [192 * D, 4], [1, D]])
50	        b = bass.AP(wo, 64 * D, [[D, 64], [192 * D, 4], [1, D]])
51	        out.append(Unit(f"bertb_wo{h}", [128, 4, D], [(lo, a), (hi, b)], PE_NORM))
52	    for b in range(4):
53	        src = up[:, 768 * b : 768 * b + 768].rearrange("(k p) n -> p k n", p=128)
54	        out.append(Unit(f"bertb_up{b}", [128, 6, 768], by_chunks(src, 3), PE_UP + 6 * b + 6))
55	    for b in range(4):
56	        src = down[768 * b : 768 * b + 768, :].rearrange("(k p) n -> p k n", p=128)
57	        out.append(Unit(f"bertb_down{b}", [128, 6, D], by_chunks(src, 3), PE_DOWN + b + 1 + b // 3))
58	    return out
~~~

Bytes of y0 from 73568 lie past the last ebf tile, hand_all, and y2 at 60064 lies below y1 at 61184. The plan places hgT at 57056 to 58496, between haT and key_own. Which lines of src write or read hgT, and are they over before hand.emit?

~~~text
$ grep -rnE '"hgT"|"hand_own"|"key_own"|"xhat3"' src
src/ebf/norm_in.py:16:    for out, g, b in (("haT", "ebf_g_a", "ebf_b_a"), ("hgT", "ebf_g_g", "ebf_b_g")):
src/ebf/hand.py:14:    norm.normalize(nc, s, t["xhat3"][:], x, t["stat"], m, 0)
src/ebf/hand.py:17:        op = nc.tensor.transpose(k.arena.bank16(0, 128, m, m * c), t["xhat3"][:, 128 * c : 128 * c + 128], t["ident"][0:m, 0:m])
src/ebf/hand.py:20:    nc.vector.tensor_copy(t["hand_own"][:].rearrange("p c q -> p (c q)"), k.arena.bank16(0, 128, 6 * m)).then_inc(s.dve, 1)
src/ebf/hand.py:22:    exchange.gather(k, t["hand_all"][:].rearrange("p r c q -> p r (c q)"), t["hand_own"][:].rearrange("p c q -> p (c q)"), "hand", "R p f -> S p R f")
src/ebf/project.py:19:        dst = t["key_own"][:, m, :].rearrange("p (g q) -> p g q", g=3)
src/ebf/project.py:50:        to, mine = t["key_all"][:, :, part].rearrange("p r m q -> p r (m q)"), t["key_own"][:, part].rearrange("p m q -> p (m q)")
src/ebf/gate.py:24:        accumulate(nc, ps, [(w.tensor[:, c, 128 * (h % 6) : 128 * (h % 6) + 128], t["hgT"][:, c, :]) for c in range(6)]).then_inc(s.pe, 1)
src/ebf/plan.py:49:            ("hgT", [128, 6, LOC], BF16, 57056),
src/ebf/plan.py:50:            ("key_own", [128, 6, OWN], BF16, 58496),
src/ebf/plan.py:62:            ("xhat3", [32, D], BF16, 54080),
src/ebf/plan.py:63:            ("hand_own", [128, 6, 32], BF16, 58496),
~~~

hgT is named in the loop head of norm_in.py line 16 and read by the gate matmuls of gate.py line 24, both ahead of hand.emit, while hand_own is written in hand.py line 20 after a wait for a later PE count. Does placing hand_own in hgT's bytes at 57056 remove the overlap with key_own, and does the check then pass?

The race names the vector engine's write of hand_own (hand.py line 20) against the gather's read of key_own (ebf/project.py line 51). ebf/plan.py lines 50 and 63 put both at 58496. Before, ebf_output.send ran ahead of hand.emit and held gpsimd on s.tx for five broadcasts and the sends; hand.emit's pow on gpsimd followed, so its pool count likely carried that order through normalize and the transposes to the copy. The change removed that tx wait and moved ebf_output.send behind hand.emit, so tx is waited for in exchange.finish, and nothing shows that key_own has left. Moving hand_own to 57056, 384 bytes inside hgT, keeps the early waits away. The PE readers of hgT in gate.py line 24 precede the transposes that the copy waits for.

~~~diff
--- a/src/ebf/plan.py
+++ b/src/ebf/plan.py
@@ -60,7 +60,7 @@
             ("sel", [LOC, OWN], BF16, 27040),
             ("ha_own", [128, 6, OWN], BF16, 66944),
             ("xhat3", [32, D], BF16, 54080),
-            ("hand_own", [128, 6, 32], BF16, 58496),
+            ("hand_own", [128, 6, 32], BF16, 57056),
         ],
     )
 def units(ins, pbpad, pid):
~~~

The race on hand_own and key_own should be gone, since their bytes no longer overlap and hgT is dead by then. The check likely passes; another tile laid over a source still being sent in cerebras is the remaining risk.

~~~text
tile_stack_bertb_ebf_cerebras.py: 41 modules, 1855 lines
Relative error of output 0 in the simulator: 3.541e-03
Relative error of output 1 in the simulator: 5.658e-03
Relative error of output 2 in the simulator: 6.309e-03
1 passed
~~~

The fix was run again with one part left out at a time (lines of the changed kernel):
- src/bertb/ffn.py:17: needed; without it: E   concourse.bass_interp.WorkerRaceCondition: Worker process crashed during simulation: 1 (exit code 1), 2 (exit code 1), 3 (exit code 1), 4 (exit code 1), 5 (exit code 1), 6 (exit code 1), 7 (exit c
- src/ebf/plan.py:63: needed; without it: E   concourse.bass_interp.WorkerRaceCondition: Worker process crashed during simulation: 1 (exit code 1), 2 (exit code 1), 3 (exit code 1), 4 (exit code 1), 5 (exit code 1), 6 (exit code 1), 7 (exit c

## Why

The schedule.py hunk puts vec.transpose behind attend.emit, whose PE wait on s.dve no longer counts the vector copy out of PSUM bank 0; ffn.project writes that bank after waits on own, rows0 and mx. The first run reports PsumBankConflict. The second, with a PE wait on s.dve added, reports RaceCondition: hand.emit writes hand_own over key_own, both at 58496. With hand_own at 57056 the check passed; leaving out either part failed. No run restored ebf_output.send's s.tx wait, so its part is not isolated.

The first fix named only moved ebf tiles and the delayed y0 send as risks; hand_own and key_own already shared 58496.

In these runs, reusing bank 0 or key_own's bytes failed once the earlier wait was moved or dropped, and the kernel passed with a wait for the copy and hand_own elsewhere.

Read before the verdict: src/bertb/attend.py:60-135, src/bertb/attend.py:1-60, src/common/vec.py:1-45, src/bertb/ffn.py:1-72, src/schedule.py:1-72, src/bertb/attend.py:128-180, src/bertb/project.py:28-107, src/ebf/taps.py:1-40, src/common/exchange.py:1-60, src/bertb/load.py:1-45.
